# Will this change to a Trainium2 kernel pass its check?

The kernel runs 4 model parts in a row (aimv2, gmlpb, mamba370, rnnt) on the 8 cores of one Trainium2 chip. It is written with Tile and Bass and kept as a source tree under src/, which a build step joins into one file. The check builds it, runs it in the instruction-level simulator with the race detector on, and compares the outputs with a reference. The source before the change passes.

## The change

~~~diff
--- a/src/aimv2/attention.py
+++ b/src/aimv2/attention.py
@@ -9,18 +9,18 @@
 from src.common.lanes import Steps
 from src.common.pe import warm
 from src.common.section import behind, finished, section
-from src.gmlpb import dense_in
+from src.gmlpb import offset
 from src.gmlpb.position import Turn, pad, permute
 WEIGHTS = {1: "k", 2: "q", 3: "v"}
 FRONT = ("SQ0", "SQ1", "RT0", "SC0", "RT1", "T0", "SC1", "T1", "D0", "SQ2", "Wk", "D1", "RT2", "SC2", "k0a", "SQ3", "T2", "Wq", "RT3", "Ek0a",
          "D2", "q0a", "SC3", "SQ5", "T3", "Eq0a", "SQ4", "D3", "RT4", "SQ6", "SC4", "k0b", "SC5", "Ek0b", "T4", "SQ7", "q0b", "SQ8", "D4", "T5",
          "Eq0b", "RT6", "M0_0", "SC6", "D5", "SC7", "T6", "V0", "M1_0", "R0_0", "D6", "SQ9", "T7", "V1", "RT8", "M2_0", "R1_0", "V2", "D7", "SC8",
          "M3_0", "R2_0", "SC9", "T8", "R3_0", "k1", "D8", "Ek1", "T9", "D9", "M0_1", "R0_1", "V3", "M1_1", "R1_1", "EV0", "V4", "M2_1", "R2_1",
-         "V5", "M3_1", "R3_1", "k2", "Ek2", "V6", "M0_2", "R0_2", "M1_2", "R1_2", "V7", "M2_2", "R2_2", "M3_2", "R3_2", "EV1", "q1", "CL0", "CP0",
-         "Eq1")
+         "V5", "M3_1", "R3_1", "WS0", "WS1", "k2", "Ek2", "V6", "M0_2", "R0_2", "M1_2", "R1_2", "V7", "M2_2", "R2_2", "WS2", "M3_2", "R3_2", "EV1", "q1", "CL0", "CP0",
+         "WS3", "WS4", "Eq1")
 BACK = ("S0_0", "CN0", "S0_1", "B0_0", "B0_1", "M4_0", "X0_0", "R4_0", "V8", "X0_1", "M5_0", "R5_0", "V9", "S0_2", "EV2", "B0_2", "M6_0", "X0_2",
         "R6_0", "P0_0", "S0_3", "M7_0", "B0_3", "R7_0", "P0_1", "X0_3", "M4_1", "R4_1", "S0_4", "B0_4", "M5_1", "R5_1", "X0_4", "P0_2", "M6_1",
-        "R6_1", "P0_3", "M7_1", "R7_1", "P0_4", "M4_2", "R4_2", "M5_2", "R5_2", "M6_2", "R6_2", "M7_2", "R7_2", "CL1", "q2", "Eq2", "S1_0",
+        "R6_1", "P0_3", "M7_1", "R7_1", "P0_4", "M4_2", "R4_2", "M5_2", "R5_2", "M6_2", "R6_2", "M7_2", "R7_2", "CL1", "WS5", "WS6", "WS7", "q2", "Eq2", "S1_0",
         "S1_1", "CP1", "CN1", "NA0", "M8_0", "R8_0", "B1_0", "B1_1", "X1_0", "PL0", "PD0", "M9_0", "R9_0", "X1_1", "S1_2", "B1_2", "M8_1", "R8_1",
         "P1_0", "X1_2", "M9_1", "R9_1", "P1_1", "S1_3", "B1_3", "M8_2", "R8_2", "X1_3", "P1_2", "M9_2", "R9_2", "CL2", "S1_4", "B1_4", "P1_3",
         "CP2", "X1_4", "CN2", "S2_0", "P1_4", "B2_0", "X2_0", "NA1", "S2_1", "B2_1", "X2_1", "S2_2", "B2_2", "PL1", "X2_2", "PD1", "P2_0", "S2_3",
@@ -50,10 +50,10 @@
         heads.scale("v", w["v"], nc.gpsimd, k.pool)
         steps = {"SQ": norm.square, "RT": norm.root, "SC": norm.scale, "T": norm.turn, "D": norm.drain, "V": heads.values, "EV": heads.values_out,
                  "M": scores.rows, "R": scores.reduce, "CL": scores.close, "CP": scores.spread, "CN": scores.spread_out,
-                 "S": attend.score, "B": attend.bias, "X": attend.weights, "P": attend.product, "NA": attend.normalize, "PL": attend.turn, "PD": attend.place}
+                 "S": attend.score, "B": attend.bias, "X": attend.weights, "P": attend.product, "WS": lambda t: offset.row_sum(k, s, t), "NA": attend.normalize, "PL": attend.turn, "PD": attend.place}
         def run(names):
             for name in names:
-                if name[0] == "W":
+                if name in ("Wk", "Wq"):
                     heads.scale(name[1], w[name[1]], nc.vector, k.dve)
                 elif name[0] in "kq":
                     heads.project(name)
@@ -77,30 +77,33 @@
         permuted = k.pool.n
         s.need(nc.gpsimd, "SC9")
         own = own_rows(k, own_lane, pid)
-        run(BACK)
+        run(BACK[:-2])
         turn = Turn(k)
         k.pool.hold(nc.tensor, permuted)
-        turn.tiles(k.bank[0:4], 4)
-        vector_lane.hold(nc.tensor, rows)
-        s.need(nc.tensor, "PD2", "NA2")
-        vectors_at = [(row, name, third) for row, name in ((0, "gs"), (32, "bs")) for third in range(3)]
-        engines = ((nc.vector, k.dve), (nc.scalar, k.act))
-        counts = [dense_in.spread(k, row, k.bank[4 + i], third) for i, (row, _, third) in enumerate(vectors_at[:4])]
-        turned = [turn.copy(*at) for at in engines * 2]
-        spreads = [dense_in.spread_out(k, name, k.bank[4 + i], third, counts[i], *engines[i % 2]) for i, (_, name, third) in enumerate(vectors_at[:4])]
-        for lane, c in turned:
-            lane.hold(nc.tensor, c)
-        counts = [dense_in.spread(k, row, k.bank[i], third) for i, (row, _, third) in enumerate(vectors_at[4:])]
-        warm(k, k.bank[2], 1)
-        spreads += [dense_in.spread_out(k, name, k.bank[i], third, counts[i], *engines[i % 2]) for i, (_, name, third) in enumerate(vectors_at[4:])]
-        finished(k, ["gs", "bs"], *spreads[4:])
+        turn.tiles(k.bank[0:2], 4)
+        run(BACK[-2:])
+        turn.tiles(k.bank[2:4], 6)
         s.need(nc.gpsimd, "V9", "q2")
         permute(k, range(4))
+        vector_lane.hold(nc.gpsimd, rows)
+        k.pool.hold(nc.tensor, offset.diagonal(k, s))
+        s.need(nc.tensor, "PD2", "NA2")
+        engines = ((nc.vector, k.dve), (nc.scalar, k.act))
+        banks = k.bank[4:8]
+        counts = [offset.product(k, i, bank) for i, bank in enumerate(banks)]
+        turned = [turn.copy(*at) for at in engines * 2]
+        added = [offset.product_out(k, i, bank, counts[i], *engines[i % 2]) for i, bank in enumerate(banks)]
+        lane, c = turned[0]
+        lane.hold(nc.tensor, c)
+        warm(k, k.bank[0], 4)
+        finished(k, "goff", *added[2:])
+        finished(k, ["wsum", "wdiag", "prow"], (k.pe, counts[3]))
         finished(k, "wposT", *turned[2:])
         finished(k, "send1a", s.at["PD1"])
         finished(k, "send1b", s.at["PD2"])
         finished(k, "recv2", (k.pool, padded))
-        finished(k, list(vectors.PLAN), (vector_lane, rows))
+        finished(k, [n for n in vectors.PLAN if n != "bsrep"], (vector_lane, rows))
+        finished(k, "bsrep", (k.pe, counts[3]))
         finished(k, ["xo_0", "xo_1", "gm_0", "gm_1"], (own_lane, own))
         behind(k)
 
--- a/src/aimv2/dense.py
+++ b/src/aimv2/dense.py
@@ -5,7 +5,7 @@
 from src.common.dims import ACT, GELU, LN_EXP, SILU
 from src.common.section import finished, section
 from src.gmlpb import dense_in
-from src.gmlpb.loads import constants, order_positions
+from src.gmlpb.loads import constants
 from src.gmlpb.position import Turn, pad
 from src.mamba370 import weights
 ISSUE = {0: "rin1", 1: "down01", 2: "win1", 4: "win2", 5: "win0"}
@@ -48,11 +48,11 @@
         k.act(nc.scalar.activation(k["hf"][:], k["hdt"][:, 1, :], ACT.Exp))
         copied[0].hold(nc.tensor, copied[1])
         k.dve.hold(nc.tensor, ready[-2])
-        halves = [(k.bank[b], slice(256 * i, 256 * i + 256)) for i, b in enumerate((0, 4))]
-        counts = [first_sums(k, 0, bank, cols=cols, late=(gate_up.GROUPS[-1][0], ready[-1])) for bank, cols in halves]
+        pieces = [(k.bank[0], slice(0, 384)), (k.bank[4], slice(384, 512))]
+        counts = [first_sums(k, 0, bank, cols=cols, late=(gate_up.GROUPS[-1][0], ready[-1])) for bank, cols in pieces]
         sums = gate_up.later(k, 0, (k.bank[1], k.bank[2]))
-        ready = dense_in.norm_in(k, [lambda i=i, h=h: first_out(k, 0, *h, counts[i]) for i, h in enumerate(halves)], k.bank[4])
-        k.stream.issue("down11")
+        ready = dense_in.norm_in(k, [(lambda i=i, p=p: first_out(k, 0, *p, counts[i]), p[1]) for i, p in enumerate(pieces)], k.bank[4])
+        k.stream.issue("wout1")
         nc.scalar.preload_act_table_set(GELU)
         left = gate_up.later_out(k, 0, (k.bank[1], k.bank[2]), sums)
         k.io[0].hold(nc.tensor, rows)
@@ -70,7 +70,6 @@
         k.act.hold(nc.tensor, done[2])
         turn.tiles(k.bank[0:2], 2)
         sums = gate_up.later(k, 1, (k.bank[2], k.bank[4]))
-        order_positions(k)
         dense_in.gelu_first(k, counts, banks)
         gelued = k.act.n
         for _ in range(2):
--- a/src/common/vectors.py
+++ b/src/common/vectors.py
@@ -7,9 +7,9 @@
 PLAN = {
     "rows": (CONST + 3488, [ROWS, 128], BF16),
     "cols": (CONST + 1280, [128, ROWS], F32),
-    "urows": (CONST + 4032, [16, 96], BF16),
-    "ucols": (CONST + 4224, [96, 16], F32),
-    "srows": (CONST + 768, [44, 128], BF16),
+    "urows": (CONST + 4032, [18, 96], BF16),
+    "ucols": (CONST + 1152, [96, 18], F32),
+    "bsrep": (CONST + 768, [97, 192], BF16),
     "skip": (CONST + 4288, [128, 2], BF16),
     "hdt": (CONST + 4320, [128, 2, 4], BF16),
     "hf": (CONST + 4352, [128, 4], F32),
@@ -29,9 +29,11 @@
     for f in range(2):
         lane.dma(start(out=rows[lo + 4 * f:lo + 4 * f + 4, :], in_=taps[:, bass.ds(pid * 256 + 128 * f, 128)]))
         lane.dma(start(out=rows[lo + 8 + 4 * f:lo + 12 + 4 * f, :], in_=taps[:, 2048 + 128 * f:2176 + 128 * f]))
-    lane.dma(start(out=k["urows"][:], in_=ins["gmlpb_b_in0"][0:1536].rearrange("(u p) -> u p", p=96)))
-    for row, n in ((0, "g"), (32, "b")):
-        lane.dma(start(out=k["srows"][row:row + 12, :], in_=ins[f"gmlpb_{n}_s0"].rearrange("(k p) -> k p", p=128)))
+    lane.dma(start(out=k["urows"][0:16, :], in_=ins["gmlpb_b_in0"][0:1536].rearrange("(u p) -> u p", p=96)))
+    g, b = (ins[f"gmlpb_{n}_s0"][bass.ds(pid * 192, 192)] for n in "gb")
+    lane.dma(start(out=k["urows"][16:18, :], in_=g.rearrange("(q p) -> q p", p=96)))
+    lane.dma(start(out=k["bsrep"][0:96, :], in_=b.partition_broadcast(96)))
+    lane.dma(start(out=k["prow"][96:97, :], in_=ins["gmlpb_b_pos0"].rearrange("t o -> o t")))
     for h in range(4):
         out = k["skip"][64 * (h % 2):64 * (h % 2) + 64, h // 2:h // 2 + 1]
         lane.dma(start(out=out, in_=ins["mamba370_skip"][h:h + 1].partition_broadcast(64), allow_slow_non_contiguous=True))
@@ -42,6 +44,6 @@
 def turn(k, banks):
     view, c = flip(k, banks[0], k["rows"], ROWS, 1)
     flip_out(k, k["cols"][:].unsqueeze(1), view, c)
-    view, c = flip(k, banks[1], k["urows"], 16, 1, 96)
+    view, c = flip(k, banks[1], k["urows"], 18, 1, 96)
     flip_out(k, k["ucols"][:].unsqueeze(1), view, c)
 
--- a/src/gmlpb/dense_in.py
+++ b/src/gmlpb/dense_in.py
@@ -10,19 +10,10 @@
         out.append((f"win{f // 1024}", f % 1024, step))
         f, n = f + step, n - step
     return out
-def spread(k, row, bank, third):
-    for i in range(4):
-        pick = k["ident"][row:row + 12, row + 4 * third + i:row + 4 * third + i + 1].to_broadcast([12, ABC])
-        last = k.nc.tensor.matmul(bank[0:ABC, 128 * i:128 * i + 128], pick, k["srows"][row:row + 12, :], start=True, stop=True)
-    return k.pe(last)
-def spread_out(k, name, bank, third, count, engine, lane):
-    k.pe.hold(engine, count)
-    copy = engine.copy if engine is k.nc.scalar else engine.tensor_copy
-    return lane, lane(copy(k[name][:, 512 * third:512 * third + 512], bank[0:ABC, :]))
-def norm_in(k, halves, bank):
+def norm_in(k, pieces, bank):
     nc, dve, act = k.nc, k.dve, k.act
     x, st, xn = k["y0_0"], k["gstats"], k["gxn"]
-    c = moments(k, st[:, 0:2], st[:, 8:20], ((dve, add(), x[:, 256 * i:256 * i + 256]) for i, add in enumerate(halves)))
+    c = moments(k, st[:, 0:2], st[:, 8:20], ((dve, add(), x[:, cols]) for add, cols in pieces))
     act.hold(nc.vector, rstd(k, st[:, 2:3], st[:, 1:2], [(dve, c)]))
     c = dve(nc.vector.tensor_scalar(xn[:], x[:, 0:DIM], st[:, 0:1], st[:, 2:3], ALU.subtract, ALU.mult))
     dve.hold(nc.tensor, c)
@@ -51,14 +42,9 @@
     st = k["gstats"]
     return rstd(k, st[:, 2:3], st[:, 1:2], [(k.dve, ready)])
 def scale_second(k, ready):
-    nc, dve = k.nc, k.dve
-    v, vn, st = k["gv"], k["gvn"], k["gstats"]
-    k.act.hold(nc.vector, ready)
-    dve(nc.vector.tensor_scalar(vn[:], v[:], st[:, 0:1], st[:, 2:3], ALU.subtract, ALU.mult))
-    dve.hold(nc.vector)
-    dve(nc.vector.tensor_tensor(vn[:], vn[:], k["gs"][:], ALU.mult))
-    dve.hold(nc.vector)
-    return dve(nc.vector.tensor_tensor(vn[:], vn[:], k["bs"][:], ALU.add))
+    st = k["gstats"]
+    k.act.hold(k.nc.vector, ready)
+    return k.dve(k.nc.vector.tensor_scalar(k["gvn"][:], k["gv"][:], st[:, 0:1], st[:, 2:3], ALU.subtract, ALU.mult))
 def first_half(k, banks):
     nc, pe, out = k.nc, k.pe, []
     for g, (u0, cnt) in enumerate(U_GROUPS):
--- a/src/gmlpb/dense_out.py
+++ b/src/gmlpb/dense_out.py
@@ -27,7 +27,7 @@
         pe.hold(nc.vector, c)
         added = dve(nc.vector.tensor_tensor(y[:], k.bank[5][0:ABC, :], k["y0_0"][:, 0:512], ALU.add))
         finished(k, "y1", (dve, added))
-        first_sums(k, 1, k.bank[7], 9, 16)
+        first_sums(k, 1, k.bank[7], 8, 16)
         rest = Feed(rest_sums(k, k.bank[0], 0, 10))
         rest.take(1)
         sent = norm_in(k, added, k.bank[6])
--- a/src/gmlpb/loads.py
+++ b/src/gmlpb/loads.py
@@ -1,4 +1,4 @@
-from src.common.dims import A, AB, ABC, CORES, rows_a
+from src.common.dims import A, AB, ABC, rows_a
 from src.gmlpb.config import DIM, HALF, T
 ALL = slice(None)
 def _w_in(j):
@@ -20,13 +20,6 @@
 def constants(k, lane):
     ins, row, start = k.ins, k["brow"], k.nc.sync.dma_start
     lane.dma(start(out=row[32:33, :], in_=ins["gmlpb_b_in0"].unsqueeze(0)[:, HALF:2 * HALF]))
-    lane.dma(start(out=row[64:65, 768:1536], in_=ins["gmlpb_b_pos0"].rearrange("t o -> o t")))
     lane.dma(start(out=row[96:97, 0:512], in_=ins["gmlpb_b_out0"].unsqueeze(0)))
     return lane.n
-def order_positions(k):
-    row, copy = k["brow"][64:65, :], k.nc.vector.tensor_copy
-    out, src = row[:, 0:768].rearrange("o (c l) -> o c l", c=CORES), row[:, 768:1536]
-    copy(out[:, :, 0:A].rearrange("o c (i j) -> o c i j", i=10), src[:, 0:480].rearrange("o (i c j) -> o c i j", i=10, c=CORES))
-    copy(out[:, :, A:AB], src[:, 480:512].rearrange("o (c r) -> o c r", c=CORES))
-    return k.dve(copy(out[:, :, AB:ABC], src[:, 512:768].rearrange("o (c r) -> o c r", c=CORES)))
 
--- /dev/null
+++ b/src/gmlpb/offset.py
@@ -0,0 +1,28 @@
+from src.common.dims import A, AB, ABC, ACT, ALU, CORES
+from src.gmlpb.config import TILE
+def row_sum(k, s, t):
+    nc, name = k.nc, f"wp{t // 4}"
+    k.stream.ready(nc.scalar, name)
+    s.take(nc.scalar, "junk", f"WS{t}")
+    s.mark(f"WS{t}", k.act, nc.scalar.activation(k["junk"][0:ABC, 0:768], k[name][:, t % 4, :], ACT.Copy, accum_out=k["wsum"][:, t:t + 1]))
+def diagonal(k, s):
+    g, d, copy = k.nc.gpsimd, k["wdiag"], k.nc.gpsimd.tensor_copy
+    s.need(g, "WS7")
+    g.tensor_tensor(d[0:ABC], k["ident"][0:ABC, 0:ABC].unsqueeze(1).to_broadcast([ABC, CORES, ABC]), k["wsum"][:].unsqueeze(2).to_broadcast([ABC, CORES, ABC]), ALU.mult)
+    g.memset(k["bsrep"][ABC:ABC + 1, :], 1.0)
+    out, src = d[ABC:ABC + 1], k["prow"][ABC:ABC + 1, :]
+    copy(out[:, :, 0:A].rearrange("o c (i j) -> o c i j", i=10), src[:, 0:480].rearrange("o (i c j) -> o c i j", i=10, c=CORES))
+    copy(out[:, :, A:AB], src[:, 480:512].rearrange("o (c r) -> o c r", c=CORES))
+    c = k.pool(copy(out[:, :, AB:ABC], src[:, 512:768].rearrange("o (c r) -> o c r", c=CORES)))
+    for h in range(2):
+        k.stream.release(f"wp{h}", k.pool, c)
+    return c
+def product(k, i, bank):
+    q, th = divmod(i, 2)
+    return k.pe(k.nc.tensor.matmul(bank[0:ABC, 0:384], k["bsrep"][:, TILE * q:TILE * q + TILE], k["wdiag"][:, 4 * th:4 * th + 4, :], start=True, stop=True))
+def product_out(k, i, bank, count, engine, lane):
+    q, th = divmod(i, 2)
+    k.pe.hold(engine, count)
+    copy = engine.copy if engine is k.nc.scalar else engine.tensor_copy
+    return lane, lane(copy(k["goff"][:, q, 384 * th:384 * th + 384], bank[0:ABC, 0:384]))
+
--- a/src/gmlpb/plan.py
+++ b/src/gmlpb/plan.py
@@ -1,4 +1,4 @@
-from src.common.arena import EXTRA, RECV
+from src.common.arena import CONST, EXTRA, RECV
 from src.common.arena import WORK as W
 from src.common.dims import ABC, BF16, CORES, F32
 from src.gmlpb.config import DIM, HALF, T
@@ -7,8 +7,10 @@
     **{f"wpp{i}": (WPP[i], [ABC, CORES, ABC], BF16) for i in range(8)},
     "y1": (W + 15552, [ABC, DIM], BF16),
     "wposT": (W + 20480, [128, CORES, T], BF16),
-    "gs": (W + 41728, [ABC, HALF], BF16),
-    "bs": (W + 44800, [ABC, HALF], BF16),
+    "goff": (W + 41728, [ABC, 2, T], F32),
+    "wsum": (CONST + 1632, [ABC, CORES], F32),
+    "wdiag": (W + 51200, [ABC + 1, CORES, ABC], BF16),
+    "prow": (W + 52736, [128, T], BF16),
     "brow": (W + 47872, [128, HALF], BF16),
     "gxn": (W + 50976, [ABC, DIM], BF16),
     "ghT": (W + 52000, [128, 4, ABC], BF16),
--- a/src/gmlpb/spatial.py
+++ b/src/gmlpb/spatial.py
@@ -1,37 +1,34 @@
 from src.aimv2 import gate_up
 from src.aimv2.down import first_sums
-from src.common.dims import ABC
+from src.common.dims import ABC, ALU
 from src.common.section import behind, finished, section
 from src.gmlpb.config import TILE
 from src.mamba370.weights import tap_diagonals
 def spatial(k):
     nc, pe = k.nc, k.pe
     with section(k, "gmlpb_spatial"):
-        recv, wposT, one = k["recv2"], k["wposT"], k["ones"]
-        row = slice(64, 65)
+        recv, wposT = k["recv2"], k["wposT"]
         copied, started = [], False
-        tap_diagonals(k)
         for q in range(2):
             for th in range(2):
                 ps = k.bank[2 * q + th]
                 for c in range(8):
-                    mm = nc.tensor.matmul(ps[0:ABC, 0:384], recv[:, c, TILE * q:TILE * q + TILE], wposT[:, c, 384 * th:384 * th + 384], start=c == 0, stop=False)
+                    mm = nc.tensor.matmul(ps[0:ABC, 0:384], recv[:, c, TILE * q:TILE * q + TILE], wposT[:, c, 384 * th:384 * th + 384], start=c == 0, stop=c == 7)
                     if not started:
                         started = True
                         pe.hold(nc.sync, pe(mm))
-                        k.stream.issue("wout1")
-                n = pe(nc.tensor.matmul(ps[0:ABC, 0:384], one[row, 0:ABC], k["brow"][row, 384 * th:384 * th + 384], start=False, stop=True))
-                engine, lane = (nc.vector, k.dve) if th else (nc.scalar, k.act)
-                pe.hold(engine, n)
-                copy = engine.tensor_copy if th else engine.copy
-                copied.append((lane, lane(copy(k[f"send3_{q}"][:, 4 * th:4 * th + 4, :], ps[0:ABC, 0:384].rearrange("p (c t) -> p c t", c=4)))))
+                        k.stream.issue("down10")
+                pe.hold(nc.vector, pe(mm))
+                out, off = (t.rearrange("p (c t) -> p c t", c=4) for t in (ps[0:ABC, 0:384], k["goff"][:, q, 384 * th:384 * th + 384]))
+                copied.append((k.dve, k.dve(nc.vector.scalar_tensor_tensor(k[f"send3_{q}"][:, 4 * th:4 * th + 4, :], out, k["ucols"][:, 16 + q:17 + q], off, ALU.mult, ALU.add))))
         for q in range(2):
-            finished(k, f"send3_{q}", copied[2 * q], copied[2 * q + 1])
+            finished(k, f"send3_{q}", copied[2 * q + 1])
         for b in range(4):
             finished(k, f"bank{b}", (pe, pe.n), copied[b])
         behind(k)
+        tap_diagonals(k)
         sums = gate_up.later(k, 2, (k.bank[5], k.bank[6]))
         gate_up.later_out(k, 2, (k.bank[5], k.bank[6]), sums)
-        last = first_sums(k, 1, k.bank[7], 0, 9)
+        last = first_sums(k, 1, k.bank[7], 0, 8)
         finished(k, "bank7", (pe, last))
 
--- a/src/schedule.py
+++ b/src/schedule.py
@@ -11,8 +11,8 @@
 from src.rnnt.last import last
 from src.rnnt import loads as rnnt_loads
 LOADS = [*gmlpb_loads.POSITION, *aimv2_loads.FIRST[:11], mamba_loads.W_IN[0], *aimv2_loads.FIRST[11:], *mamba_loads.W_IN[1:],
-         rnnt_loads.GATES[1], *aimv2_loads.DOWN[0], *gmlpb_loads.W_IN, *aimv2_loads.DOWN[1][:2], *gmlpb_loads.W_OUT,
-         aimv2_loads.DOWN[1][2], rnnt_loads.GATES[0], *rnnt_loads.GATES[2:], *mamba_loads.W_OUT[0], *mamba_loads.W_OUT[1], *rnnt_loads.DENSE]
+         rnnt_loads.GATES[1], *aimv2_loads.DOWN[0], *gmlpb_loads.W_IN, *gmlpb_loads.W_OUT, *aimv2_loads.DOWN[1],
+         rnnt_loads.GATES[0], *rnnt_loads.GATES[2:], *mamba_loads.W_OUT[0], *mamba_loads.W_OUT[1], *rnnt_loads.DENSE]
 SLOT = [*range(13),
         0, 13, 1,
         2, 3,
@@ -21,9 +21,9 @@
         7, 0, 2,
         8, 9,
         10, 11, 12,
-        7, 2, 10,
-        13, 1, 11, 4,
-        5, 6, 8, 9, 12]
+        7, 2, 8,
+        13, 1, 9, 4,
+        5, 6, 10, 11, 12]
 def run(k):
     attention(k)
     turn = "R e S t -> S e R t"
~~~

## Review

The change replaces the tiles gs and bs by two columns of ucols and a precomputed offset tile goff, and moves weight loads between stream slots. Which files does src/ hold, so that each side of the change can be located?

~~~text
$ wc -l src/*
     1 src/NAME
    78 src/aimv2/attend.py
   105 src/aimv2/attention.py
     8 src/aimv2/config.py
    83 src/aimv2/dense.py
    34 src/aimv2/down.py
    69 src/aimv2/gate_up.py
    31 src/aimv2/loads.py
    44 src/aimv2/norm.py
    48 src/aimv2/plan.py
    61 src/aimv2/project.py
    43 src/aimv2/qkv.py
    40 src/aimv2/scores.py
   206 src/build.py
    19 src/common/arena.py
    40 src/common/consts.py
    10 src/common/dims.py
    22 src/common/exchange.py
    36 src/common/kit.py
    42 src/common/lanes.py
    15 src/common/norms.py
    39 src/common/outputs.py
    40 src/common/pe.py
    27 src/common/section.py
    44 src/common/stream.py
    46 src/common/vectors.py
     2 src/gmlpb/config.py
    83 src/gmlpb/dense_in.py
    48 src/gmlpb/dense_out.py
    31 src/gmlpb/loads.py
    25 src/gmlpb/plan.py
    30 src/gmlpb/position.py
    36 src/gmlpb/spatial.py
    26 src/main.py
     4 src/mamba370/config.py
    33 src/mamba370/link.py
    12 src/mamba370/loads.py
    52 src/mamba370/mix.py
    89 src/mamba370/own.py
    48 src/mamba370/plan.py
    48 src/mamba370/project.py
    97 src/mamba370/sequence.py
    55 src/mamba370/steps.py
    26 src/mamba370/weights.py
     3 src/rnnt/config.py
    27 src/rnnt/drive.py
    53 src/rnnt/last.py
    14 src/rnnt/loads.py
    61 src/rnnt/loop.py
    98 src/rnnt/mlp.py
    21 src/rnnt/plan.py
    43 src/schedule.py
  2296 total
~~~

The listing showed 52 files, most of them short, with src/schedule.py at 43 lines. Which loads and slots stand in LOADS and SLOT before the change, and in which order do the sections run?

~~~text
$ cat -n src/schedule.py | sed -n '1,43p'
1	from src.aimv2 import loads as aimv2_loads
2	from src.aimv2.attention import attention
3	from src.aimv2.dense import dense
4	from src.common import exchange, outputs
5	from src.common.dims import ABC
6	from src.gmlpb import loads as gmlpb_loads
7	from src.gmlpb.dense_out import dense_out
8	from src.gmlpb.spatial import spatial
9	from src.mamba370 import loads as mamba_loads
10	from src.mamba370.sequence import sequence
11	from src.rnnt.last import last
12	from src.rnnt import loads as rnnt_loads
13	LOADS = [*gmlpb_loads.POSITION, *aimv2_loads.FIRST[:11], mamba_loads.W_IN[0], *aimv2_loads.FIRST[11:], *mamba_loads.W_IN[1:],
14	         rnnt_loads.GATES[1], *aimv2_loads.DOWN[0], *gmlpb_loads.W_IN, *aimv2_loads.DOWN[1][:2], *gmlpb_loads.W_OUT,
15	         aimv2_loads.DOWN[1][2], rnnt_loads.GATES[0], *rnnt_loads.GATES[2:], *mamba_loads.W_OUT[0], *mamba_loads.W_OUT[1], *rnnt_loads.DENSE]
16	SLOT = [*range(13),
17	        0, 13, 1,
18	        2, 3,
19	        14,
20	        4, 5, 6,
21	        7, 0, 2,
22	        8, 9,
23	        10, 11, 12,
24	        7, 2, 10,
25	        13, 1, 11, 4,
26	        5, 6, 8, 9, 12]
27	def run(k):
28	    attention(k)
29	    turn = "R e S t -> S e R t"
30	    exchange.send(k, (k["recv1a"][:], k["send1a"][:], turn), (k["recv1b"][:], k["send1b"][:], turn))
31	    dense(k)
32	    exchange.send(k, (k["recv2"][0:ABC], k["gvn"][:].rearrange("p (s f) -> p s f", s=8), "R t S f -> S t R f"))
33	    spatial(k)
34	    exchange.send(k, *[(k[f"recv3_{q}"][:], k[f"send3_{q}"][:], "R f S t -> S f R t") for q in range(2)])
35	    dense_out(k)
36	    exchange.send(k, (k["recv4"][:], k["send4"][:], "R p q l -> S p R q l"))
37	    arrived = k.nc.gpsimd.tensor_copy(k["ghalf"][0:1, 0:1], k["recv4"][0:1, 0, 0, 0:1])
38	    early = outputs.gather_early(k, arrived)
39	    sequence(k)
40	    exchange.send(k, *[(k[f"recv5_{f}"][:], k[f"send5_{f}"][:], "R p S l -> S p R l") for f in range(2)])
41	    outputs.store_early(k, *early)
42	    last(k)
43	    outputs.late(k)
~~~

The listing also placed the streaming code in src/common/stream.py with 44 lines. How do issue, ready and release work, and what does an issue wait for?

~~~text
$ cat -n src/common/stream.py | sed -n '1,44p'
1	from src.common.arena import RING, SLOT, SLOTS
2	from src.common.lanes import Lane
3	from src.common.section import finished
4	class Stream:
5	    def __init__(self, k, loads, slots):
6	        self.k, self.loads, self.next = k, loads, 0
7	        self.lane = [Lane(k.tc, f"slot{s}") for s in range(SLOTS + 1)]
8	        self.slot = {load[0]: s for load, s in zip(loads, slots, strict=True)}
9	        self.holder, self.freed = {}, set()
10	        self.credit, self.arrival = {}, {}
11	        k.lanes += self.lane
12	        k.loose |= set(self.lane)
13	    def restart(self):
14	        self.credit, self.arrival = {}, {}
15	    def take(self, engine):
16	        name, shape, _ = self.loads[self.next]
17	        s = self.slot[name]
18	        old = self.holder.get(s)
19	        assert old is None or old in self.freed, f"{name} would overwrite {old}, which is still in use"
20	        for lane, count in self.credit.pop(s, ()):
21	            lane.hold(engine, count)
22	        self.holder[s] = name
23	        self.next += 1
24	        return self.k.place(name, RING + SLOT * s, shape)
25	    def issue(self, upto):
26	        k = self.k
27	        while upto not in self.holder.values() or self.holder[self.slot[upto]] != upto:
28	            name, _, parts = self.loads[self.next]
29	            t, lane = self.take(k.nc.sync), self.lane[self.slot[name]]
30	            for where, src in parts(k):
31	                lane.dma(k.nc.sync.dma_start(out=t[where], in_=src))
32	            self.arrival[name] = lane.n
33	            finished(k, name, (lane, lane.n))
34	    def ready(self, engine, *names):
35	        for name in names:
36	            if name in self.arrival:
37	                self.lane[self.slot[name]].hold(engine, self.arrival[name])
38	    def release(self, name, lane, count, last=True):
39	        s = self.slot[name]
40	        arrived = [(self.lane[s], self.arrival[name])] if name in self.arrival else []
41	        finished(self.k, name, *arrived, (lane, count))
42	        if last:
43	            self.credit[s] = ((lane, count),)
44	            self.freed.add(name)
~~~

src/common/stream.py showed that take() holds only the last release credit of a slot and asserts that the old holder is freed. What is the attention section before the change up to run(BACK), in particular the orders around permuted and rows?

~~~text
$ cat -n src/aimv2/attention.py | sed -n '1,80p'
1	from src.aimv2.attend import Attend
2	from src.aimv2.config import TILES
3	from src.aimv2.loads import gain, own_rows, qkv_weight, x_tile
4	from src.aimv2.norm import Norm
5	from src.aimv2.qkv import Heads
6	from src.aimv2.scores import Scores
7	from src.common import consts, vectors
8	from src.common.dims import LN_EXP
9	from src.common.lanes import Steps
10	from src.common.pe import warm
11	from src.common.section import behind, finished, section
12	from src.gmlpb import dense_in
13	from src.gmlpb.position import Turn, pad, permute
14	WEIGHTS = {1: "k", 2: "q", 3: "v"}
15	FRONT = ("SQ0", "SQ1", "RT0", "SC0", "RT1", "T0", "SC1", "T1", "D0", "SQ2", "Wk", "D1", "RT2", "SC2", "k0a", "SQ3", "T2", "Wq", "RT3", "Ek0a",
16	         "D2", "q0a", "SC3", "SQ5", "T3", "Eq0a", "SQ4", "D3", "RT4", "SQ6", "SC4", "k0b", "SC5", "Ek0b", "T4", "SQ7", "q0b", "SQ8", "D4", "T5",
17	         "Eq0b", "RT6", "M0_0", "SC6", "D5", "SC7", "T6", "V0", "M1_0", "R0_0", "D6", "SQ9", "T7", "V1", "RT8", "M2_0", "R1_0", "V2", "D7", "SC8",
18	         "M3_0", "R2_0", "SC9", "T8", "R3_0", "k1", "D8", "Ek1", "T9", "D9", "M0_1", "R0_1", "V3", "M1_1", "R1_1", "EV0", "V4", "M2_1", "R2_1",
19	         "V5", "M3_1", "R3_1", "k2", "Ek2", "V6", "M0_2", "R0_2", "M1_2", "R1_2", "V7", "M2_2", "R2_2", "M3_2", "R3_2", "EV1", "q1", "CL0", "CP0",
20	         "Eq1")
21	BACK = ("S0_0", "CN0", "S0_1", "B0_0", "B0_1", "M4_0", "X0_0", "R4_0", "V8", "X0_1", "M5_0", "R5_0", "V9", "S0_2", "EV2", "B0_2", "M6_0", "X0_2",
22	        "R6_0", "P0_0", "S0_3", "M7_0", "B0_3", "R7_0", "P0_1", "X0_3", "M4_1", "R4_1", "S0_4", "B0_4", "M5_1", "R5_1", "X0_4", "P0_2", "M6_1",
23	        "R6_1", "P0_3", "M7_1", "R7_1", "P0_4", "M4_2", "R4_2", "M5_2", "R5_2", "M6_2", "R6_2", "M7_2", "R7_2", "CL1", "q2", "Eq2", "S1_0",
24	        "S1_1", "CP1", "CN1", "NA0", "M8_0", "R8_0", "B1_0", "B1_1", "X1_0", "PL0", "PD0", "M9_0", "R9_0", "X1_1", "S1_2", "B1_2", "M8_1", "R8_1",
25	        "P1_0", "X1_2", "M9_1", "R9_1", "P1_1", "S1_3", "B1_3", "M8_2", "R8_2", "X1_3", "P1_2", "M9_2", "R9_2", "CL2", "S1_4", "B1_4", "P1_3",
26	        "CP2", "X1_4", "CN2", "S2_0", "P1_4", "B2_0", "X2_0", "NA1", "S2_1", "B2_1", "X2_1", "S2_2", "B2_2", "PL1", "X2_2", "PD1", "P2_0", "S2_3",
27	        "B2_3", "P2_1", "X2_3", "S2_4", "B2_4", "P2_2", "X2_4", "P2_3", "P2_4", "NA2", "PL2", "PD2")
28	def attention(k):
29	    nc = k.nc
30	    with section(k, "aimv2_attention"):
31	        s = Steps(k)
32	        norm, heads, scores = Norm(k, s), Heads(k, s), Scores(k, s, (6, 7))
33	        attend = Attend(k, s, scores)
34	        nc.scalar.preload_act_table_set(LN_EXP)
35	        ready = consts.first(k)
36	        ga, w, own_lane, vector_lane = k.io[TILES], dict(zip("kqv", k.io[TILES + 1:TILES + 4])), k.io[TILES + 4], k.io[TILES + 5]
37	        for i in range(TILES):
38	            x_tile(k, i)
39	            if i == 0:
40	                gain(k, ga)
41	            if i in WEIGHTS:
42	                qkv_weight(k, WEIGHTS[i], w[WEIGHTS[i]])
43	        k.stream.issue("gate4")
44	        k.pool.hold(nc.tensor, ready)
45	        k.pool.hold(nc.scalar, ready)
46	        k.pool.hold(nc.vector, ready)
47	        warm(k, k.bank[7], 8)
48	        ga.hold(nc.gpsimd)
49	        s.mark("ga", k.pool, nc.gpsimd.tensor_copy(k["ga"][:], k["garows"][:]))
50	        heads.scale("v", w["v"], nc.gpsimd, k.pool)
51	        steps = {"SQ": norm.square, "RT": norm.root, "SC": norm.scale, "T": norm.turn, "D": norm.drain, "V": heads.values, "EV": heads.values_out,
52	                 "M": scores.rows, "R": scores.reduce, "CL": scores.close, "CP": scores.spread, "CN": scores.spread_out,
53	                 "S": attend.score, "B": attend.bias, "X": attend.weights, "P": attend.product, "NA": attend.normalize, "PL": attend.turn, "PD": attend.place}
54	        def run(names):
55	            for name in names:
56	                if name[0] == "W":
57	                    heads.scale(name[1], w[name[1]], nc.vector, k.dve)
58	                elif name[0] in "kq":
59	                    heads.project(name)
60	                elif name[0:2] in ("Ek", "Eq"):
61	                    heads.project_out(name[1:])
62	                else:
63	                    kind = name.rstrip("0123456789_")
64	                    steps[kind](*[int(n) for n in name[len(kind):].split("_")])
65	        pid = nc.gpsimd.partition_id()
66	        rows = vectors.load(k, vector_lane, pid)
67	        run(FRONT)
68	        s.need(nc.gpsimd, "SQ7")
69	        k.pool.hold(nc.gpsimd)
70	        k.pool(nc.gpsimd.memset(k["v"][:, :, 128:129], 1.0))
71	        k.pool.hold(nc.tensor)
72	        consts.rest(k)
73	        k.pool.hold(nc.gpsimd)
74	        padded = pad(k, nc.gpsimd, k.pool, "recv2")
75	        k.pool.hold(nc.gpsimd)
76	        permute(k, range(4, 8))
77	        permuted = k.pool.n
78	        s.need(nc.gpsimd, "SC9")
79	        own = own_rows(k, own_lane, pid)
80	        run(BACK)
~~~

The schedule and stream files leave open how counts are kept. How do Lane, hold, dma and Steps with take, mark and need work?

~~~text
$ cat -n src/common/lanes.py | sed -n '1,42p'
1	class Lane:
2	    def __init__(self, tc, name):
3	        self.sem, self.n, self.seen = tc.alloc_semaphore(name), 0, {}
4	    def restart(self):
5	        self.n, self.seen = 0, {}
6	    def __call__(self, inst, by=1):
7	        inst.then_inc(self.sem, by)
8	        self.n += by
9	        return self.n
10	    def dma(self, inst):
11	        return self(inst, 16)
12	    def hold(self, engine, count=None):
13	        count = self.n if count is None else count
14	        if count > self.seen.get(engine.engine, 0):
15	            engine.wait_ge(self.sem, count)
16	            self.seen[engine.engine] = count
17	class Ring:
18	    def __init__(self, items):
19	        self.items, self.turn = list(items), -1
20	        self.credit = [None] * len(self.items)
21	    def take(self, *engines):
22	        self.turn += 1
23	        credit = self.credit[self.turn % len(self.items)]
24	        for lane, count in credit or ():
25	            for engine in engines:
26	                lane.hold(engine, count)
27	        return self.items[self.turn % len(self.items)]
28	    def give(self, *credit):
29	        self.credit[self.turn % len(self.items)] = credit
30	class Steps:
31	    def __init__(self, k):
32	        self.k, self.at, self.reader = k, {}, {}
33	    def need(self, engine, *names):
34	        for name in names:
35	            lane, count = self.at[name]
36	            lane.hold(engine, count)
37	    def mark(self, name, lane, inst):
38	        self.at[name] = (lane, lane(inst))
39	    def take(self, engine, buffer, reader):
40	        if buffer in self.reader:
41	            self.need(engine, self.reader[buffer])
42	        self.reader[buffer] = reader
~~~

The diff moves ucols to CONST + 1152 and adds bsrep at CONST + 768. What do PLAN and the loads of the vectors file look like before the change?

~~~text
$ cat -n src/common/vectors.py | sed -n '1,46p'
1	import concourse.bass as bass
2	from src.common.arena import CONST
3	from src.common.dims import BF16, F32, SEQ
4	from src.common.pe import flip, flip_out
5	FIRST = {"gmlpb_g_a0": 0, "gmlpb_b_a0": 4, "mamba370_g_a": 8, "mamba370_g_o": 16, "taps": 32, "rnnt_g_m": 48, "rnnt_b_m": 52, "rnnt_b_mup": 56, "rnnt_b_in": 72, "rnnt_b_o": 84}
6	ROWS = 88
7	PLAN = {
8	    "rows": (CONST + 3488, [ROWS, 128], BF16),
9	    "cols": (CONST + 1280, [128, ROWS], F32),
10	    "urows": (CONST + 4032, [16, 96], BF16),
11	    "ucols": (CONST + 4224, [96, 16], F32),
12	    "srows": (CONST + 768, [44, 128], BF16),
13	    "skip": (CONST + 4288, [128, 2], BF16),
14	    "hdt": (CONST + 4320, [128, 2, 4], BF16),
15	    "hf": (CONST + 4352, [128, 4], F32),
16	    "h0": (CONST + 1664, [SEQ, 512], BF16),
17	    "ghalf": (CONST + 4640, [128, 4], F32),
18	}
19	def column(k, name, n):
20	    return k["cols"][:, FIRST[name]:FIRST[name] + n]
21	def load(k, lane, pid):
22	    nc, ins, rows = k.nc, k.ins, k["rows"]
23	    start = nc.gpsimd.dma_start
24	    for name, lo in FIRST.items():
25	        if name != "taps":
26	            src = ins[name].rearrange("(k p) -> k p", p=128)
27	            lane.dma(start(out=rows[lo:lo + src.shape[0], :], in_=src))
28	    taps, lo = ins["mamba370_taps"], FIRST["taps"]
29	    for f in range(2):
30	        lane.dma(start(out=rows[lo + 4 * f:lo + 4 * f + 4, :], in_=taps[:, bass.ds(pid * 256 + 128 * f, 128)]))
31	        lane.dma(start(out=rows[lo + 8 + 4 * f:lo + 12 + 4 * f, :], in_=taps[:, 2048 + 128 * f:2176 + 128 * f]))
32	    lane.dma(start(out=k["urows"][:], in_=ins["gmlpb_b_in0"][0:1536].rearrange("(u p) -> u p", p=96)))
33	    for row, n in ((0, "g"), (32, "b")):
34	        lane.dma(start(out=k["srows"][row:row + 12, :], in_=ins[f"gmlpb_{n}_s0"].rearrange("(k p) -> k p", p=128)))
35	    for h in range(4):
36	        out = k["skip"][64 * (h % 2):64 * (h % 2) + 64, h // 2:h // 2 + 1]
37	        lane.dma(start(out=out, in_=ins["mamba370_skip"][h:h + 1].partition_broadcast(64), allow_slow_non_contiguous=True))
38	    for i, n in enumerate(("dt_bias", "a_log")):
39	        lane.dma(start(out=k["hdt"][:, i, :], in_=ins[f"mamba370_{n}"].partition_broadcast(128)))
40	    lane.dma(start(out=k["h0"][:], in_=ins["rnnt_h0"]))
41	    return lane.n
42	def turn(k, banks):
43	    view, c = flip(k, banks[0], k["rows"], ROWS, 1)
44	    flip_out(k, k["cols"][:].unsqueeze(1), view, c)
45	    view, c = flip(k, banks[1], k["urows"], 16, 1, 96)
46	    flip_out(k, k["ucols"][:].unsqueeze(1), view, c)
~~~

The aimv2 tiles share WORK with goff, wdiag and prow. At which offsets do the aimv2 tiles lie, in particular junk?

~~~text
$ cat -n src/aimv2/plan.py | sed -n '1,48p'
1	from src.aimv2.config import DIM, T, TILES
2	from src.common.arena import CONST, EXTRA, RECV
3	from src.common.arena import WORK as W
4	from src.common.dims import ABC, BF16, D, F32, OWN
5	XN, PT = 4, 8
6	PLAN = {
7	    "hT": (W, [128, 8, T], BF16),
8	    "wqkv": (W + 20480, [128, 3, 8, 128], BF16),
9	    "qT": (W + 26624, [128, T], BF16),
10	    "kT": (W + 29184, [128, T], BF16),
11	    "v": (W + 31744, [128, 10, 132], BF16),
12	    "garows": (W + 34400, [128, 8], BF16),
13	    "ga": (W + 34400 + 256, [128, 8], F32),
14	    "stats1": (W + 34688, [128, 2, 16], F32),
15	    "junk": (W + 34816, [128, DIM], BF16),
16	    "squares": (W + 31744, [128, DIM], BF16),
17	    **{f"xn{i}": (W + 36864 + 2048 * i, [128, DIM], BF16) for i in range(XN)},
18	    **{f"xt{i}": (W + 45056 + 2048 * i, [128, DIM], BF16) for i in range(TILES)},
19	    **{f"pT{i}": (W + 38912 + 1024 * i, [128, 512], BF16) for i in range(PT)},
20	    "diag": (W + 47104, [128, 4, 128], BF16),
21	    "nmb0": (W + 48128, [128, 512], BF16),
22	    "nmb1": (W + 49152, [128, 512], BF16),
23	    "mixn": (W + 50176, [128, 4, 128], BF16),
24	    "send1a": (RECV + 14848, [128, 8, ABC], BF16),
25	    "send1b": (EXTRA + 6144, [128, 8, D], BF16),
26	    "mx": (CONST + 5216, [128, 10, 4], F32),
27	    "nm": (CONST + 5376, [128, 10], F32),
28	    "rinv": (CONST + 5440, [128, 12], F32),
29	    "recv1a": (RECV, [128, 8, ABC], BF16),
30	    "recv1b": (RECV + 1536, [128, 8, D], BF16),
31	    "x1_0": (W, [ABC, DIM], F32),
32	    "x1_1": (W + 4096, [128, 512], F32),
33	    "h2_0": (W + 6144, [ABC, DIM], BF16),
34	    "h2_1": (W + 8192, [128, 512], BF16),
35	    "h2T": (W + 9216, [128, 8, OWN], BF16),
36	    "y0_0": (W + 12352, [ABC, DIM], BF16),
37	    "y0_1": (W + 14400, [128, 512], BF16),
38	    "stats2": (W + 15424, [128, 16], F32),
39	    "hid": (W + 32768, [128, 22, OWN], BF16),
40	    "sg0": (W + 39808, [128, 3, OWN], BF16),
41	    "sg1": (W + 40768, [128, 3, OWN], BF16),
42	    "dth": (W + 15488, [128, 5, D], BF16),
43	    "dpart": (W + 55968, [128, 5, D], F32),
44	    "xo_0": (W + 59136, [ABC, DIM], BF16),
45	    "xo_1": (W + 61184, [128, 512], BF16),
46	    "gm_0": (W + 62208, [ABC, DIM], BF16),
47	    "gm_1": (W + 64256, [128, 512], BF16),
48	}
~~~

Placement read so far: xt3 begins at W+51200 and xt4 at W+53248, each 2048 bytes, so prow (W+52736, 1536 bytes) crosses both. The pre-change load order puts vectors.load before run(FRONT). Another hazard is the stream slot order. How does x_tile write xt3 and xt4, and on which queue and lane?

~~~text
$ cat -n src/aimv2/loads.py | sed -n '1,31p'
1	import concourse.bass as bass
2	from src.common.dims import A, AB, ABC, B, C, D
3	ALL = slice(None)
4	def _cols(name, lo, n, k0=0, k1=1024):
5	    return lambda k: [(ALL, k.ins[name][k0:k1, lo:lo + n].rearrange("(k p) n -> p k n", p=128))]
6	def _two(lo, n):
7	    return lambda k: [((ALL, i), k.ins[f"aimv2_w_{m}"][:, lo:lo + n].rearrange("(k p) n -> p k n", p=128)) for i, m in enumerate(("gate", "up"))]
8	def _down(n, j, cnt):
9	    return lambda k: [((ALL, slice(0, cnt)), k.ins["aimv2_w_down"][1024 * j:1024 * j + 128 * cnt, 512 * n:512 * n + 512].rearrange("(k p) n -> p k n", p=128))]
10	FIRST = [(f"wo{j}", [128, 4, 1024], _cols("aimv2_w_o", 0, 1024, 512 * j, 512 * j + 512)) for j in range(2)]
11	for _j in range(5):
12	    FIRST += [(f"{m}{_j}", [128, 8, 512], _cols(f"aimv2_w_{m}", 512 * _j, 512)) for m in ("gate", "up")]
13	FIRST += [("gu5", [128, 2, 8, 256], _two(2560, 256))]
14	DOWN = [[(f"down{n}{j}", [128, 8, 512], _down(n, j, cnt)) for j, cnt in enumerate((8, 8, 6))] for n in range(2)]
15	def x_tile(k, i):
16	    k.io[i].dma(k.nc.sync.dma_start(out=k[f"xt{i}"][:], in_=k.ins["aimv2_x"][128 * i:128 * i + 128, :]))
17	def gain(k, lane):
18	    lane.dma(k.nc.sync.dma_start(out=k["garows"][:], in_=k.ins["aimv2_g_a"].rearrange("(p k) -> p k", k=8)))
19	def qkv_weight(k, n, lane):
20	    lane.dma(k.nc.sync.dma_start(out=k["wqkv"][:, "qkv".index(n)], in_=k.ins[f"aimv2_w_{n}"].rearrange("(p k) n -> p k n", k=8)))
21	def own_rows(k, lane, pid):
22	    nc, x, g = k.nc, k.ins["aimv2_x"], k.ins["aimv2_g_m"]
23	    abc, d = k["xo_0"], k["xo_1"]
24	    lane.dma(nc.gpsimd.dma_start(out=abc[0:A, :], in_=x[0:480, :].rearrange("(i r) f -> i r f", i=10)[:, bass.ds(pid * 6, 6), :]))
25	    for out, lo, hi, n in ((abc[A:AB, :], 480, 512, B), (abc[AB:ABC, :], 512, 768, C)):
26	        lane.dma(nc.gpsimd.dma_start(out=out, in_=x[lo:hi, :][bass.ds(pid * n, n), :]))
27	    for n in range(2):
28	        lane.dma(nc.gpsimd.dma_start(out=d[D * n:D * n + D, :], in_=x[768:1280, 512 * n:512 * n + 512][bass.ds(pid * D, D), :]))
29	        lane.dma(nc.gpsimd.dma_start(out=k["gm_1"][D * n:D * n + D, :], in_=g[512 * n:512 * n + 512].partition_broadcast(D)))
30	    lane.dma(nc.gpsimd.dma_start(out=k["gm_0"][:], in_=g.partition_broadcast(ABC)))
31	    return lane.n
~~~

The same overlap concerns the readers. Which engines read the xt tiles in square and scale?

~~~text
$ cat -n src/aimv2/norm.py | sed -n '1,44p'
1	from src.aimv2.plan import XN
2	from src.common.dims import ACT, ALU, BF16
3	from src.common.norms import rstd
4	ON_DVE = (1, 4, 7)
5	ON_ACT = (5, 7, 9)
6	ROOTS = {0: 1, 1: 2, 2: 3, 3: 4, 4: 6, 6: 8, 8: 10}
7	class Norm:
8	    def __init__(self, k, s):
9	        self.k, self.s = k, s
10	    def square(self, i):
11	        k, s, nc, xt, out = self.k, self.s, self.k.nc, self.k[f"xt{i}"], self.k["stats1"][:, 0, i:i + 1]
12	        if i in ON_DVE:
13	            k.io[i].hold(nc.vector)
14	            s.take(nc.vector, "squares", f"SQ{i}")
15	            s.mark(f"SQ{i}", k.dve, nc.vector.scalar_tensor_tensor(k["squares"][:], xt[:], 1 / 1024, xt[:], ALU.mult, ALU.mult, accum_out=out))
16	        else:
17	            k.io[i].hold(nc.scalar)
18	            s.take(nc.scalar, "junk", f"SQ{i}")
19	            s.mark(f"SQ{i}", k.act, nc.scalar.activation(k["junk"][:], xt[:], ACT.Square, scale=1 / 32, accum_out=out))
20	    def root(self, i):
21	        k, s, hi = self.k, self.s, ROOTS[i]
22	        c = rstd(k, k["stats1"][:, 1, i:hi], k["stats1"][:, 0, i:hi], [s.at[f"SQ{t}"] for t in range(i, hi)])
23	        s.at.update({f"RT{t}": (k.act, c) for t in range(i, hi)})
24	    def scale(self, i):
25	        k, s, nc = self.k, self.s, self.k.nc
26	        s.need(nc.vector, f"RT{i}")
27	        k.io[i].hold(nc.vector)
28	        s.take(nc.vector, f"xn{i % XN}", f"T{i}")
29	        s.mark(f"SC{i}", k.dve, nc.vector.tensor_scalar(k[f"xn{i % XN}"][:], k[f"xt{i}"][:], k["stats1"][:, 1, i:i + 1], None, ALU.mult))
30	    def turn(self, i):
31	        k, s, nc = self.k, self.s, self.k.nc
32	        s.need(nc.tensor, f"SC{i}")
33	        s.take(nc.tensor, i % 2, f"D{i}")
34	        ps = k.bank[i % 2][:].bitcast(BF16).rearrange("p (k n) -> p k n", k=8)
35	        src = k[f"xn{i % XN}"][:].rearrange("r (p k) -> r k p", k=8)
36	        for t in range(8):
37	            last = nc.tensor.transpose(ps[:, t, :], src[:, t, :], k["ident"][:])
38	        s.mark(f"T{i}", k.pe, last)
39	    def drain(self, i):
40	        k, s, nc = self.k, self.s, self.k.nc
41	        out, ps = k["hT"][:, :, 128 * i:128 * i + 128], k.bank[i % 2][:].bitcast(BF16).rearrange("p (k n) -> p k n", k=8)
42	        engine, lane, copy = (nc.scalar, k.act, nc.scalar.copy) if i in ON_ACT else (nc.vector, k.dve, nc.vector.tensor_copy)
43	        s.need(engine, f"T{i}")
44	        s.mark(f"D{i}", lane, copy(out, ps))
~~~

gpsimd runs heads.scale for v before vectors.load. What does Heads.scale wait for on gpsimd?

~~~text
$ cat -n src/aimv2/qkv.py | sed -n '1,43p'
1	from src.aimv2.config import CHUNKS, VTILES
2	from src.common.dims import ALU
3	BANK = {"k0a": 2, "q0a": 3, "k0b": 2, "q0b": 3, "k1": 2, "k2": 3, "q1": 2, "q2": 6}
4	VBANK = (4, 5, 4)
5	class Heads:
6	    def __init__(self, k, s):
7	        self.k, self.s = k, s
8	    def scale(self, w, lane, engine, mine):
9	        k, s, t = self.k, self.s, self.k["wqkv"][:, "qkv".index(w)]
10	        lane.hold(engine)
11	        s.need(engine, "ga")
12	        if engine is k.nc.vector:
13	            last = engine.tensor_tensor(t, t, k["ga"][:].unsqueeze(2).to_broadcast([128, 8, 128]), ALU.mult)
14	        else:
15	            for kt in range(8):
16	                last = engine.tensor_scalar(t[:, kt], t[:, kt], k["ga"][:, kt:kt + 1], None, ALU.mult)
17	        s.mark("W" + w, mine, last)
18	    def project(self, name):
19	        k, s, nc, (c0, n) = self.k, self.s, self.k.nc, CHUNKS[name[1:]]
20	        s.need(nc.tensor, "W" + name[0], *[f"D{i}" for i in range(c0 // 128, (c0 + n) // 128)])
21	        s.take(nc.tensor, BANK[name], "E" + name)
22	        for kt in range(8):
23	            last = nc.tensor.matmul(k.bank[BANK[name]][:, 0:n], k["wqkv"][:, "qkv".index(name[0]), kt, :], k["hT"][:, kt, c0:c0 + n], start=kt == 0, stop=kt == 7)
24	        s.mark(name, k.pe, last)
25	    def project_out(self, name):
26	        k, s, nc, (c0, n) = self.k, self.s, self.k.nc, CHUNKS[name[1:]]
27	        s.need(nc.scalar, name)
28	        s.mark("E" + name, k.act, nc.scalar.copy(k[name[0] + "T"][:, c0:c0 + n], k.bank[BANK[name]][:, 0:n]))
29	    def values(self, i):
30	        k, s, nc, g = self.k, self.s, self.k.nc, i // 4
31	        bank, at = k.bank[VBANK[g]], 128 * (i % 4)
32	        s.need(nc.tensor, "Wv", f"D{i}")
33	        if i % 4 == 0:
34	            s.take(nc.tensor, VBANK[g], f"EV{g}")
35	        for kt in range(8):
36	            last = nc.tensor.matmul(bank[:, at:at + 128], k["hT"][:, kt, 128 * i:128 * i + 128], k["wqkv"][:, 2, kt, :], start=kt == 0, stop=kt == 7)
37	        s.mark(f"V{i}", k.pe, last)
38	    def values_out(self, g):
39	        k, s, nc, (r0, cnt) = self.k, self.s, self.k.nc, VTILES[g]
40	        s.need(nc.scalar, f"V{r0 + cnt - 1}")
41	        s.mark(f"EV{g}", k.act, nc.scalar.copy(k["v"][:, r0:r0 + cnt, 0:128], k.bank[VBANK[g]][:, 0:128 * cnt].rearrange("p (r e) -> p r e", e=128)))
42	def chunk(w, tile):
43	    return f"E{w}{next(c for c, (c0, n) in CHUNKS.items() if c0 <= 128 * tile < c0 + n)}"
~~~

xt3 covers W+51200 to W+53248 on all 128 rows and its readers run in FRONT after vectors.load; gpsimd waited before it for garows and the v weight. The new slot order may meet a holder not freed. When are groups freed in the dense section?

~~~text
$ cat -n src/aimv2/dense.py | sed -n '1,80p'
1	from src.aimv2 import gate_up
2	from src.aimv2.down import first_out, first_sums
3	from src.aimv2.project import Own
4	from src.common import vectors
5	from src.common.dims import ACT, GELU, LN_EXP, SILU
6	from src.common.section import finished, section
7	from src.gmlpb import dense_in
8	from src.gmlpb.loads import constants, order_positions
9	from src.gmlpb.position import Turn, pad
10	from src.mamba370 import weights
11	ISSUE = {0: "rin1", 1: "down01", 2: "win1", 4: "win2", 5: "win0"}
12	def dense(k):
13	    nc = k.nc
14	    with section(k, "aimv2_dense"):
15	        own, turn = Own(k), Turn(k)
16	        rows = constants(k, k.io[0])
17	        k.stream.issue("gu5")
18	        own.last_sums()
19	        own.sums(0)
20	        own.last_root()
21	        c = own.sums(1)
22	        k.pe.hold(nc.sync, c)
23	        k.stream.issue("wpg")
24	        ready = [own.last_turn(k.bank[6])]
25	        own.root()
26	        turn.tiles(k.bank[4:6], 0)
27	        for lane, c in ready:
28	            lane.hold(nc.tensor, c)
29	        gate_up.ahead(k, 0, (k.bank[0], k.bank[1]))
30	        ready += own.turn((k.bank[7], k.bank[6]))
31	        gate_up.ahead(k, 1, (k.bank[2], k.bank[3]))
32	        k.stream.take(nc.vector)
33	        nc.scalar.preload_act_table_set(SILU)
34	        for _ in range(2):
35	            copied = turn.copy(nc.scalar, k.act)
36	        def behind(g):
37	            if g == 0:
38	                vectors.turn(k, k.bank[6:8])
39	                pad(k, nc.vector, k.dve, "wposT")
40	            if g in ISSUE:
41	                k.stream.issue(ISSUE[g])
42	            if g == 1:
43	                weights.halves(k)
44	            if 2 <= g <= 4:
45	                weights.fold(k, g - 2)
46	        ready = gate_up.gate_up(k, ready, behind)
47	        nc.scalar.preload_act_table_set(LN_EXP)
48	        k.act(nc.scalar.activation(k["hf"][:], k["hdt"][:, 1, :], ACT.Exp))
49	        copied[0].hold(nc.tensor, copied[1])
50	        k.dve.hold(nc.tensor, ready[-2])
51	        halves = [(k.bank[b], slice(256 * i, 256 * i + 256)) for i, b in enumerate((0, 4))]
52	        counts = [first_sums(k, 0, bank, cols=cols, late=(gate_up.GROUPS[-1][0], ready[-1])) for bank, cols in halves]
53	        sums = gate_up.later(k, 0, (k.bank[1], k.bank[2]))
54	        ready = dense_in.norm_in(k, [lambda i=i, h=h: first_out(k, 0, *h, counts[i]) for i, h in enumerate(halves)], k.bank[4])
55	        k.stream.issue("down11")
56	        nc.scalar.preload_act_table_set(GELU)
57	        left = gate_up.later_out(k, 0, (k.bank[1], k.bank[2]), sums)
58	        k.io[0].hold(nc.tensor, rows)
59	        k.io[0].hold(nc.vector, rows)
60	        done = dense_in.second_half(k, ready, [k.bank[b] for b in (0, 4, 1)], left)
61	        nc.scalar.preload_act_table_set(LN_EXP)
62	        c = dense_in.norm_second(k, done)
63	        ready = dense_in.rstd_second(k, c)
64	        send = dense_in.scale_second(k, ready)
65	        finished(k, "gvn", (k.dve, send))
66	        nc.scalar.preload_act_table_set(GELU)
67	        banks = [k.bank[b] for b in (3, 6, 7, 5)]
68	        k.act.hold(nc.tensor, done[0])
69	        counts = dense_in.first_half(k, banks)
70	        k.act.hold(nc.tensor, done[2])
71	        turn.tiles(k.bank[0:2], 2)
72	        sums = gate_up.later(k, 1, (k.bank[2], k.bank[4]))
73	        order_positions(k)
74	        dense_in.gelu_first(k, counts, banks)
75	        gelued = k.act.n
76	        for _ in range(2):
77	            turned = turn.copy(nc.vector, k.dve)
78	        last = k.pe.n
79	        end = gate_up.later_out(k, 1, (k.bank[2], k.bank[4]), sums)
80	        finished(k, "wposT", turned)
~~~

The slots 8 to 12 now hold wout0, wout1 and the down1 pieces. Which groups of gate and up weights are released by which step of gate_up?

~~~text
$ cat -n src/aimv2/gate_up.py | sed -n '1,69p'
1	from src.common.dims import ABC, ACT, ALU, D, OWN
2	from src.common.lanes import Ring
3	AHEAD = [(0, 3), (3, 3)]
4	WHOLE = [(6, 2)]
5	PART = [(8, 5), (13, 5), (18, 4)]
6	GROUPS = AHEAD + WHOLE + PART
7	LATER = [(8, 4), (12, 5), (17, 5)]
8	FIRST, LAST, ALL = (0, ABC), (ABC, D), (0, OWN)
9	def _weight(k, which, f):
10	    if f < 20:
11	        name = f"{('gate', 'up')[which]}{f // 4}"
12	        return name, k[name][:, :, 128 * (f % 4):128 * (f % 4) + 128]
13	    return "gu5", k["gu5"][:, which, :, 128 * (f - 20):128 * (f - 20) + 128]
14	def _sums(k, pair, tiles, tokens, width, free=True):
15	    (f0, cnt), (t0, n) = tiles, tokens
16	    for f in range(f0, f0 + cnt):
17	        counts = []
18	        for which in range(2):
19	            name, w = _weight(k, which, f)
20	            k.stream.ready(k.nc.tensor, name)
21	            at = width * (f - f0) + (t0 if width == OWN else 0)
22	            for kt in range(8):
23	                last = k.nc.tensor.matmul(pair[which][:, at:at + n], w[:, kt, :], k["h2T"][:, kt, t0:t0 + n], start=kt == 0, stop=kt == 7)
24	            if f == f0 + cnt - 1 or f % 4 == 3:
25	                counts.append(k.pe(last))
26	        if free and (f % 4 == 3 or f == 21):
27	            for m in ("gate", "up") if f < 20 else ():
28	                k.stream.release(f"{m}{f // 4}", k.pe, k.pe.n)
29	            if f == 21:
30	                k.stream.release("gu5", k.pe, k.pe.n)
31	    return counts
32	def ahead(k, g, pair):
33	    _sums(k, pair, AHEAD[g], LAST, OWN, False)
34	def later(k, g, pair):
35	    return _sums(k, pair, LATER[g], LAST, D)
36	def later_out(k, g, pair, counts):
37	    nc, (f0, cnt) = k.nc, LATER[g]
38	    view = [p[:, 0:D * cnt].rearrange("p (i t) -> p i t", t=D) for p in pair]
39	    th, part = k["dth"][:, 0:cnt], k["dpart"][:, 0:cnt]
40	    k.pe.hold(nc.scalar, counts[0])
41	    k.dve.hold(nc.scalar)
42	    c = k.act(nc.scalar.activation(th, view[0], ACT.Tanh, scale=0.5))
43	    k.act.hold(nc.vector, c)
44	    k.dve(nc.vector.scalar_tensor_tensor(part, th, 1.0, view[0], ALU.add, ALU.mult))
45	    k.pe.hold(nc.vector, counts[1])
46	    k.dve.hold(nc.vector)
47	    return k.dve(nc.vector.scalar_tensor_tensor(k["hid"][:, f0:f0 + cnt, ABC:OWN], part, 0.5, view[1], ALU.mult, ALU.mult))
48	def gate_up(k, ready, behind):
49	    nc, act, dve, hid = k.nc, k.act, k.dve, k["hid"]
50	    banks = Ring([(k.bank[2 * i], k.bank[2 * i + 1]) for i in range(2)])
51	    for lane, c in ready:
52	        lane.hold(nc.tensor, c)
53	    sg_read = {}
54	    for g, (f0, cnt) in enumerate(GROUPS):
55	        pair = banks.take(nc.tensor)
56	        tokens, width = (FIRST, OWN) if g < 2 else (ALL, OWN) if g < 3 else (FIRST, ABC)
57	        read = _sums(k, pair, (f0, cnt), tokens, width, g < 3)
58	        sg = k[f"sg{g % 2}"][:].rearrange("p i t -> p (i t)")[:, 0:width * cnt].rearrange("p (i t) -> p i t", t=width)
59	        view = [p[:, 0:width * cnt].rearrange("p (i t) -> p i t", t=width) for p in pair]
60	        k.pe.hold(nc.scalar, read[0])
61	        if g >= 2:
62	            dve.hold(nc.scalar, sg_read[g - 2])
63	        c = act(nc.scalar.activation(sg, view[0], ACT.Silu))
64	        act.hold(nc.vector, c)
65	        k.pe.hold(nc.vector, read[1])
66	        sg_read[g] = dve(nc.vector.tensor_tensor(hid[:, f0:f0 + cnt, 0:width], sg, view[1], ALU.mult))
67	        banks.give((act, c), (dve, sg_read[g]))
68	        behind(g)
69	    return [sg_read[g] for g in range(len(GROUPS))]
~~~

The slot order closes: later(0) frees gate2 and up2 before wout1, later(1) frees gate3 and up3 before down10. The prow overlap stays open in the changed code. Does the run report that race?

## Verdict

1. The change adds prow at W+52736, 1536 bytes per row (T=768, BF16), so up to W+54272. Its row 96 is filled by a gpsimd DMA in vectors.load.
2. aimv2/plan.py line 18 puts xt3 at W+51200..53248 and xt4 at W+53248..55296, on 128 rows. prow row 96 covers the last 512 bytes of xt3 and the first 1024 of xt4.
3. Before, b_pos0 went to brow in dense, a later section, and vectors.load wrote only CONST tiles. attention.py makes gpsimd wait for SC9 (line 78) before own_rows overwrites x tiles.
4. Now vectors.load (line 66) stands before run(FRONT) and that wait. Ahead of it gpsimd waits for garows and the v weight, on other lanes than io3 and io4. The sync DMAs of xt3 and xt4 count on io3 and io4, and the reads in SQ3, SQ4 (scalar, vector) and SC3, SC4 (vector) wait on those lanes, not on vector_lane. Nothing orders the prow write with those reads. This likely fires.
5. Closed: wdiag (W+51200..52736) is written after SC9 and WS7; goff ends at W+47872, where brow begins; bsrep, ucols, cols, wsum and h0 lie without overlap in CONST; wout0, wout1, down10, down11 and down12 take slots freed by later(0), later(1) and later(2).
6. Open, weighed low: slots of sequence and last, not read.

Forecast: data race.

## The check

~~~text
tile_stack_aimv2_gmlpb_mamba370_rnnt.py: 51 modules, 2151 lines
E   concourse.bass_interp.WorkerRaceCondition: Worker process crashed during simulation: 1 (exit code 1), 2 (exit code 1), 3 (exit code 1), 4 (exit code 1), 5 (exit code 1), 6 (exit code 1), 7 (exit code 1), 8 (exit code 1)
E   Worker 1 raised bass_rust.RaceCondition: Single-core race (core 0)
E   WRITE(timed_kernel/prow_217) without proper synchronization with prior op READ(timed_kernel/xt3_121) which is DVE instruction #10, but this WRITE is only synchronized with DVE instructions through #0. The current op is SDMA packets on SWDGE queue 0 (qPoolDynamic) engines 0,1,2,3,4,5,6,7,8,9,10,11,12,13,14,15 (#16 on engine 0).
E   Prior Instruction I-331 : DVE TensorScalarPtr wait:S[io3]>=16 out=[dt.bfloat16@timed_kernel/xn3_330_set:[[1024, 128], [1, 1024]]] in=[dt.bfloat16@timed_kernel/xt3_121_set:[[1024, 128], [1, 1024]], dt.float32@timed_kernel/stats1_229_set+19:[[32, 128], [1, 1]]] op0=AluOpType.mult reverse0=False op1=AluOpType.bypass reverse1=False apply_transpose=False is_tensor_scalar_addr=False is_scalar_tensor_tensor=False is_tensor_tensor_scan=False negate_second_output=False  update:S[dve]++1 layer=timed_kernel
E   Current Instruction I-218 :  PL DMACopy out=[dt.bfloat16@timed_kernel/prow_217_set+73728:[[768, 1], [48, 16], [1, 48]]] in=[dt.bfloat16@gmlpb_b_pos0_set:[[48, 16], [1, 1], [1, 48]]] queue=qPoolDynamic mode=Copy oob_is_err=True cce_op=AluOpType.bypass single_packet=False ant_dge_precooked=False  update:S[io15]+=16 layer=timed_kernel
E   Prior READ AP: PhysicalAccessPattern(ap=[[1024, 128], [1, 1024]], offset=0, dtype=dt.bfloat16, dynamic_ap_info=None, memref='timed_kernel/xt3_121', memsetref='timed_kernel/xt3_121_set', shape_register=None, bass_ap=None)
E   Current WRITE AP: PhysicalAccessPattern(ap=[[768, 1], [48, 16], [1, 48]], offset=73728, dtype=dt.bfloat16, dynamic_ap_info=None, memref='timed_kernel/prow_217', memsetref='timed_kernel/prow_217_set', shape_register=None, bass_ap=None)
E   Shadow view of prior READ:14
E   Shadow view of current WRITE:166
E   Prior Instruction Traceback:
E     File "test_sim_stack_aimv2_gmlpb_mamba370_rnnt.py", line 1161, in test_tile_stack_aimv2_gmlpb_mamba370_rnnt
E       _rtest()
E     File "test_sim_stack_aimv2_gmlpb_mamba370_rnnt.py", line 867, in test_tile_stack_aimv2_gmlpb_mamba370_rnnt
E       _ret = tile_stack_aimv2_gmlpb_mamba370_rnnt_kernel(tc, ins, outs)
E     File "src/main.py:26, in tile_stack_aimv2_gmlpb_mamba370_rnnt_kernel
E       schedule__run(k)
E     File "src/schedule.py:28, in schedule__run
E       aimv2_attention__attention(k)
E     File "src/aimv2/attention.py:67, in aimv2_attention__attention
E       run(aimv2_attention__FRONT)
E     File "src/aimv2/attention.py:64, in run
E       steps[kind](*[int(n) for n in name[len(kind):].split("_")])
E     File "src/aimv2/norm.py:29, in scale
E       s.mark(f"SC{i}", k.dve, nc.vector.tensor_scalar(k[f"xn{i % aimv2_plan__XN}"][:], k[f"xt{i}"][:], k["stats1"][:, 1, i:i + 1], None, common_dims__ALU.mult))
E   Current Instruction Traceback:
E     File "test_sim_stack_aimv2_gmlpb_mamba370_rnnt.py", line 1161, in test_tile_stack_aimv2_gmlpb_mamba370_rnnt
E       _rtest()
E     File "test_sim_stack_aimv2_gmlpb_mamba370_rnnt.py", line 867, in test_tile_stack_aimv2_gmlpb_mamba370_rnnt
E       _ret = tile_stack_aimv2_gmlpb_mamba370_rnnt_kernel(tc, ins, outs)
E     File "src/main.py:26, in tile_stack_aimv2_gmlpb_mamba370_rnnt_kernel
E       schedule__run(k)
E     File "src/schedule.py:28, in schedule__run
E       aimv2_attention__attention(k)
E     File "src/aimv2/attention.py:66, in aimv2_attention__attention
E       rows = common_vectors__load(k, vector_lane, pid)
E     File "src/common/vectors.py:36, in common_vectors__load
E       lane.dma(start(out=k["prow"][96:97, :], in_=ins["gmlpb_b_pos0"].rearrange("t o -> o t")))
E   caused by RuntimeError: in instruction I-218: OpDebugInfo(OpDebugInfoData { op_name: None, tensorizer_id: None, filename: Some("tile_stack_aimv2_gmlpb_mamba370_rnnt.py"), lineno: Some(363), bass_funcname: Some("common_vectors__load"), kernel_name: Some("test_tile_stack_aimv2_gmlpb_mamba370_rnnt:timed_kernel"), 
E   (The other workers' errors are in this exception's `raised`, and on stderr.)
1 failed
~~~

## Finding the cause

The check reported a data race between the prow DMA (I-218) and SC3 on xt3. The spatial section now calls tap_diagonals after behind(). Which engine and lane does tap_diagonals use, and which tile does it write?

~~~text
$ cat -n src/mamba370/weights.py | sed -n '1,26p'
1	from src.common.dims import ALU
2	from src.common.vectors import column
3	def halves(k):
4	    taps = column(k, "taps", 16)
5	    k.dve.hold(k.nc.vector)
6	    k.dve(k.nc.vector.tensor_scalar(taps, taps, 0.5, None, ALU.mult))
7	    k.dve(k.nc.vector.tensor_scalar(k["ghalf"][:], column(k, "mamba370_g_a", 8)[:, 4:8], 0.5, None, ALU.mult))
8	def fold(k, part):
9	    nc, dve, wf, cols = k.nc, k.dve, k["wf"], column(k, "mamba370_g_a", 8)
10	    name, src, n = ("wpg", k["wpg"], 260) if part == 2 else ("wzv", k["wzv"][:, part], 256)
11	    k.stream.ready(nc.vector, name)
12	    lo, g, half = 256 * part, k["ghalf"][:] if part == 0 else cols[:, 4:8], (0.5, ALU.mult) if part == 0 else (None,)
13	    for kt in range(4):
14	        last = nc.vector.tensor_scalar(wf[:, kt, lo:lo + n], src[:, kt, 0:n], cols[:, kt:kt + 1], half[0], ALU.mult, *half[1:])
15	    dve(last)
16	    dve.hold(nc.vector)
17	    for kt in range(4):
18	        last = nc.vector.scalar_tensor_tensor(wf[:, kt, lo:lo + n], src[:, kt + 4, 0:n], g[:, kt:kt + 1], wf[:, kt, lo:lo + n], ALU.mult, ALU.add)
19	    k.stream.release(name, dve, dve(last), last=part > 0)
20	def tap_diagonals(k):
21	    nc = k.nc
22	    for j in range(16):
23	        last = nc.vector.tensor_scalar(k["dtap"][:, j, :], k["ident"][:], column(k, "taps", 16)[:, j:j + 1], None, ALU.mult)
24	    for f in range(2):
25	        last = nc.vector.tensor_scalar(k["dskip"][:, f, :], k["ident"][:], k["skip"][:, f:f + 1], None, ALU.mult)
26	    k.dve(last)
~~~

Loading prow after SC9 needs a single full count for its lane; where do vector_lane, own_lane, rows and prow stand in src/ now?

~~~text
$ grep -rnE 'vector_lane|own_lane|"prow"|rows = ' src
src/aimv2/dense.py:16:        rows = constants(k, k.io[0])
src/aimv2/attention.py:36:        ga, w, own_lane, vector_lane = k.io[TILES], dict(zip("kqv", k.io[TILES + 1:TILES + 4])), k.io[TILES + 4], k.io[TILES + 5]
src/aimv2/attention.py:66:        rows = vectors.load(k, vector_lane, pid)
src/aimv2/attention.py:79:        own = own_rows(k, own_lane, pid)
src/aimv2/attention.py:88:        vector_lane.hold(nc.gpsimd, rows)
src/aimv2/attention.py:100:        finished(k, ["wsum", "wdiag", "prow"], (k.pe, counts[3]))
src/aimv2/attention.py:105:        finished(k, [n for n in vectors.PLAN if n != "bsrep"], (vector_lane, rows))
src/aimv2/attention.py:107:        finished(k, ["xo_0", "xo_1", "gm_0", "gm_1"], (own_lane, own))
src/common/vectors.py:22:    nc, ins, rows = k.nc, k.ins, k["rows"]
src/common/vectors.py:36:    lane.dma(start(out=k["prow"][96:97, :], in_=ins["gmlpb_b_pos0"].rearrange("t o -> o t")))
src/gmlpb/plan.py:13:    "prow": (W + 52736, [128, T], BF16),
src/gmlpb/offset.py:13:    out, src = d[ABC:ABC + 1], k["prow"][ABC:ABC + 1, :]
src/gmlpb/loads.py:11:            rows = w[480:512, :] if n == 4 else w[512:768, :]
src/mamba370/sequence.py:19:        rows = biases(k, k.io[0])
~~~

The lane count may be shared with scores work. Do the scores steps wait on an io lane?

~~~text
$ cat -n src/aimv2/scores.py | sed -n '1,40p'
1	from src.aimv2.config import BLOCKS
2	from src.aimv2.qkv import chunk
3	from src.common.dims import ALU, AX
4	class Scores:
5	    def __init__(self, k, s, banks):
6	        self.k, self.s, self.banks, self.turn, self.bank = k, s, banks, 0, {}
7	    def take(self, name, reader):
8	        b = self.bank[name] = self.banks[self.turn % 2]
9	        self.turn += 1
10	        self.s.take(self.k.nc.tensor, b, reader)
11	        return self.k.bank[b]
12	    def rows(self, t, j):
13	        k, s, nc, (c0, n) = self.k, self.s, self.k.nc, BLOCKS[j]
14	        s.need(nc.tensor, chunk("q", t), *sorted({chunk("k", r) for r in range(c0 // 128, (c0 + n) // 128)}))
15	        bank = self.take(f"M{t}_{j}", f"R{t}_{j}")
16	        s.mark(f"M{t}_{j}", k.pe, nc.tensor.matmul(bank[:, 0:n], k["qT"][:, 128 * t:128 * t + 128], k["kT"][:, c0:c0 + n], start=True, stop=True))
17	    def reduce(self, t, j):
18	        k, s, n = self.k, self.s, BLOCKS[j][1]
19	        s.need(k.nc.vector, f"M{t}_{j}")
20	        s.mark(f"R{t}_{j}", k.dve, k.nc.vector.tensor_reduce(k["mx"][:, t, j:j + 1], k.bank[self.bank[f"M{t}_{j}"]][:, 0:n], AX.X, ALU.max))
21	    def close(self, b):
22	        k, s, nc, (c0, n) = self.k, self.s, self.k.nc, BLOCKS[b]
23	        t0, cnt = c0 // 128, n // 128
24	        s.need(nc.vector, *[f"R{t}_{j}" for t in range(t0, t0 + cnt) for j in range(3)])
25	        k.dve(nc.vector.tensor_reduce(k["nm"][:, t0:t0 + cnt], k["mx"][:, t0:t0 + cnt, 0:3], AX.X, ALU.max, negate=True))
26	        k.dve.hold(nc.vector)
27	        s.take(nc.vector, "diag", f"CP{b}")
28	        for t in range(cnt):
29	            last = nc.vector.tensor_scalar(k["diag"][:, t, :], k["ident"][:], k["nm"][:, t0 + t:t0 + t + 1], None, ALU.mult)
30	        s.mark(f"CL{b}", k.dve, last)
31	    def spread(self, b):
32	        k, s, cnt = self.k, self.s, BLOCKS[b][1] // 128
33	        s.need(k.nc.tensor, f"CL{b}")
34	        bank = self.take(f"CP{b}", f"CN{b}")
35	        s.mark(f"CP{b}", k.pe, k.nc.tensor.matmul(bank[:, 0:128 * cnt], k["ones"][:], k["diag"][:, 0:cnt, :], start=True, stop=True))
36	    def spread_out(self, b):
37	        k, s, n = self.k, self.s, BLOCKS[b][1]
38	        s.need(k.nc.scalar, f"CP{b}")
39	        s.take(k.nc.scalar, f"nmb{b % 2}", f"B{b}_4")
40	        s.mark(f"CN{b}", k.act, k.nc.scalar.copy(k[f"nmb{b % 2}"][:, 0:n], k.bank[self.bank[f"CP{b}"]][:, 0:n]))
~~~

weights.py showed that tap_diagonals runs on nc.vector with the dve lane. The grep listed rows at attention.py lines 66, 88 and 105, and scores.py shows no wait on an io lane. The patch moves the prow load behind SC9 and takes the lane's full count there. Does the check then pass?

The message names the write of prow by the gpsimd DMA I-218 (vectors.py line 36) against SC3, the vector read of xt3, and says the write is ordered with vector instructions through #0 alone. prow lies at W+52736..54272, over the end of xt3 (W+51200..53248) and the start of xt4 (W+53248..55296). attention.py line 66 starts that DMA before run(FRONT), where SQ and SC read the x tiles; the wait for SC9 that guards such overwrites stands at line 78. The change set it off by adding the prow load to vectors.load and placing the tile over x tiles. The patch puts the DMA behind the wait for SC9, which comes after the rstd steps of the squares. The count rows is taken after it, for the uses at lines 88 and 105.

~~~diff
--- a/src/aimv2/attention.py
+++ b/src/aimv2/attention.py
@@ -63,7 +63,7 @@
                     kind = name.rstrip("0123456789_")
                     steps[kind](*[int(n) for n in name[len(kind):].split("_")])
         pid = nc.gpsimd.partition_id()
-        rows = vectors.load(k, vector_lane, pid)
+        vectors.load(k, vector_lane, pid)
         run(FRONT)
         s.need(nc.gpsimd, "SQ7")
         k.pool.hold(nc.gpsimd)
@@ -76,6 +76,7 @@
         permute(k, range(4, 8))
         permuted = k.pool.n
         s.need(nc.gpsimd, "SC9")
+        rows = vectors.positions(k, vector_lane)
         own = own_rows(k, own_lane, pid)
         run(BACK[:-2])
         turn = Turn(k)
--- a/src/common/vectors.py
+++ b/src/common/vectors.py
@@ -33,14 +33,14 @@
     g, b = (ins[f"gmlpb_{n}_s0"][bass.ds(pid * 192, 192)] for n in "gb")
     lane.dma(start(out=k["urows"][16:18, :], in_=g.rearrange("(q p) -> q p", p=96)))
     lane.dma(start(out=k["bsrep"][0:96, :], in_=b.partition_broadcast(96)))
-    lane.dma(start(out=k["prow"][96:97, :], in_=ins["gmlpb_b_pos0"].rearrange("t o -> o t")))
     for h in range(4):
         out = k["skip"][64 * (h % 2):64 * (h % 2) + 64, h // 2:h // 2 + 1]
         lane.dma(start(out=out, in_=ins["mamba370_skip"][h:h + 1].partition_broadcast(64), allow_slow_non_contiguous=True))
     for i, n in enumerate(("dt_bias", "a_log")):
         lane.dma(start(out=k["hdt"][:, i, :], in_=ins[f"mamba370_{n}"].partition_broadcast(128)))
     lane.dma(start(out=k["h0"][:], in_=ins["rnnt_h0"]))
-    return lane.n
+def positions(k, lane):
+    return lane.dma(k.nc.gpsimd.dma_start(out=k["prow"][96:97, :], in_=k.ins["gmlpb_b_pos0"].rearrange("t o -> o t")))
 def turn(k, banks):
     view, c = flip(k, banks[0], k["rows"], ROWS, 1)
     flip_out(k, k["cols"][:].unsqueeze(1), view, c)
~~~

The race on prow and xt3 should disappear, since the DMA starts after SC9 on gpsimd, and the check likely passes. The remaining doubt is code not read, such as the mamba370 placements against the moved tap_diagonals, and the tolerance of the outputs.

~~~text
tile_stack_aimv2_gmlpb_mamba370_rnnt.py: 51 modules, 2152 lines
E   concourse.bass_interp.WorkerRaceCondition: Worker process crashed during simulation: 1 (exit code 1), 2 (exit code 1), 3 (exit code 1), 4 (exit code 1), 5 (exit code 1), 6 (exit code 1), 7 (exit code 1)
E   Worker 1 raised bass_rust.RaceCondition: Single-core race (core 0)
E   WRITE(timed_kernel/dtap_2470) without proper synchronization with prior op READ(timed_kernel/goff_1223) which is DVE instruction #157, but this WRITE is only synchronized with DVE instructions through #156.
E   Prior Instruction I-2436 : DVE TensorScalarPtr wait:S[DMAHOSTGEN0_88]>=16 out=[dt.bfloat16@timed_kernel/send3_0_2435_set:[[768, 96], [1, 384]]] in=[dt.float32@bank0_set:[[512, 96], [1, 384]], dt.float32@timed_kernel/ucols_1577_set+16:[[18, 96], [1, 1]], dt.float32@timed_kernel/goff_1223_set:[[1536, 96], [1, 384]]] op0=AluOpType.mult reverse0=False op1=AluOpType.add reverse1=False apply_transpose=False is_tensor_scalar_addr=False is_scalar_tensor_tensor=True is_tensor_tensor_scan=False negate_second_output=False  update:S[dve]++1 layer=timed_kernel
E   Current Instruction I-2471 : DVE TensorScalarPtr out=[dt.bfloat16@timed_kernel/dtap_2470_set:[[2048, 128], [1, 128]]] in=[dt.bfloat16@timed_kernel/ident_103_set:[[128, 128], [1, 128]], dt.float32@timed_kernel/cols_1573_set+32:[[88, 128], [1, 1]]] op0=AluOpType.mult reverse0=False op1=AluOpType.bypass reverse1=False apply_transpose=False is_tensor_scalar_addr=False is_scalar_tensor_tensor=False is_tensor_tensor_scan=False negate_second_output=False  layer=timed_kernel
E   Prior READ AP: PhysicalAccessPattern(ap=[[1536, 96], [1, 384]], offset=0, dtype=dt.float32, dynamic_ap_info=None, memref='timed_kernel/goff_1223', memsetref='timed_kernel/goff_1223_set', shape_register=None, bass_ap=None)
E   Current WRITE AP: PhysicalAccessPattern(ap=[[2048, 128], [1, 128]], offset=0, dtype=dt.bfloat16, dynamic_ap_info=None, memref='timed_kernel/dtap_2470', memsetref='timed_kernel/dtap_2470_set', shape_register=None, bass_ap=None)
E   Shadow view of prior READ:700
E   Shadow view of current WRITE:456
E   Prior Instruction Traceback:
E     File "test_sim_stack_aimv2_gmlpb_mamba370_rnnt.py", line 1161, in test_tile_stack_aimv2_gmlpb_mamba370_rnnt
E       _rtest()
E     File "test_sim_stack_aimv2_gmlpb_mamba370_rnnt.py", line 867, in test_tile_stack_aimv2_gmlpb_mamba370_rnnt
E       _ret = tile_stack_aimv2_gmlpb_mamba370_rnnt_kernel(tc, ins, outs)
E     File "src/main.py:26, in tile_stack_aimv2_gmlpb_mamba370_rnnt_kernel
E       schedule__run(k)
E     File "src/schedule.py:33, in schedule__run
E       gmlpb_spatial__spatial(k)
E     File "src/gmlpb/spatial.py:23, in gmlpb_spatial__spatial
E       copied.append((k.dve, k.dve(nc.vector.scalar_tensor_tensor(k[f"send3_{q}"][:, 4 * th:4 * th + 4, :], out, k["ucols"][:, 16 + q:17 + q], off, common_dims__ALU.mult, common_dims__ALU.add))))
E   Current Instruction Traceback:
E     File "test_sim_stack_aimv2_gmlpb_mamba370_rnnt.py", line 1161, in test_tile_stack_aimv2_gmlpb_mamba370_rnnt
E       _rtest()
E     File "test_sim_stack_aimv2_gmlpb_mamba370_rnnt.py", line 867, in test_tile_stack_aimv2_gmlpb_mamba370_rnnt
E       _ret = tile_stack_aimv2_gmlpb_mamba370_rnnt_kernel(tc, ins, outs)
E     File "src/main.py:26, in tile_stack_aimv2_gmlpb_mamba370_rnnt_kernel
E       schedule__run(k)
E     File "src/schedule.py:33, in schedule__run
E       gmlpb_spatial__spatial(k)
E     File "src/gmlpb/spatial.py:29, in gmlpb_spatial__spatial
E       mamba370_weights__tap_diagonals(k)
E     File "src/mamba370/weights.py:23, in mamba370_weights__tap_diagonals
E       last = nc.vector.tensor_scalar(k["dtap"][:, j, :], k["ident"][:], common_vectors__column(k, "taps", 16)[:, j:j + 1], None, common_dims__ALU.mult)
E   caused by RuntimeError: in instruction I-2471: OpDebugInfo(OpDebugInfoData { op_name: None, tensorizer_id: None, filename: Some("tile_stack_aimv2_gmlpb_mamba370_rnnt.py"), lineno: Some(1194), bass_funcname: Some("mamba370_weights__tap_diagonals"), kernel_name: Some("test_tile_stack_aimv2_gmlpb_mamba370_rnnt:timed_kernel"), 
E   (The other workers' errors are in this exception's `raised`, and on stderr.)
1 failed
~~~

The race on prow is gone; the output now names dtap written by tap_diagonals over goff, read by DVE instruction #157. Where do dtap and dskip lie?

~~~text
$ cat -n src/mamba370/plan.py | sed -n '1,48p'
1	from src.common.arena import CONST, EXTRA, RECV
2	from src.common.arena import WORK as W
3	from src.common.dims import AB, BF16, CORES, F32
4	from src.mamba370.config import DIM, T
5	PLAN = {
6	    "dtap": (W + 41728, [128, 16, 128], BF16),
7	    "dskip": (W + 45824, [128, 2, 128], BF16),
8	    "hn": (W + 16896, [AB, 512], BF16),
9	    "mjunk": (W + 17920, [AB, 512], BF16),
10	    "send4": (W + 18944, [128, 4, AB], BF16),
11	    "mstats": (W + 64896, [128, 8], F32),
12	    "recv4": (RECV + 8704, [128, CORES, 4, AB], BF16),
13	    "mhT": (W + 20448, [128, 4, T], BF16),
14	    "pre": (W + 24544, [128, 4, 516], BF16),
15	    "u": (W + 28672, [128, 4, T], BF16),
16	    "zs": (W + 9728, [128, 2, T], BF16),
17	    **{n: (CONST + 2688 + 64 * i, [128, 4, 4], F32) for i, n in enumerate(("xb", "ab", "da", "runp"))},
18	    "parts": (CONST + 3744, [128, 4, 12], BF16),
19	    "runt": (CONST + 3840, [128, 4, 4], F32),
20	    "run3": (W + 47872, [12, T], BF16),
21	    "runc": (W + 51968, [128, 4, 4], F32),
22	    "dtc": (W + 52032, [128, 4, 4], F32),
23	    "vd": (W + 52096, [128, 4, 4, 64], BF16),
24	    "gt": (W + 54144, [128, 1280], BF16),
25	    "fd0": (W + 56704, [128, 1280], BF16),
26	    "fd1": (W + 16896, [128, 1280], BF16),
27	    "lt0": (W + 59264, [128, 1280], BF16),
28	    "lt1": (W + 61824, [128, 1280], BF16),
29	    "dg0": (W + 6144, [128, 4, 128], F32),
30	    "dg1": (W + 49920, [128, 4, 128], F32),
31	    "th0": (W, [128, T], BF16),
32	    "th1": (W + 1024, [128, T], BF16),
33	    "th2": (W + 2048, [128, T], BF16),
34	    "th3": (W + 3072, [128, T], BF16),
35	    "send5_0": (EXTRA + 6144, [128, CORES, AB], BF16),
36	    "send5_1": (EXTRA + 7168, [128, CORES, AB], BF16),
37	    "recv5_0": (RECV + 12800, [128, CORES, AB], BF16),
38	    "recv5_1": (RECV + 13824, [128, CORES, AB], BF16),
39	    "mg": (W + 24576, [128, 2, CORES, AB], BF16),
40	    "sq": (W + 26624, [128, 2, CORES, AB], BF16),
41	    "y2": (W + 22528, [AB, DIM], BF16),
42	    "y1T": (W + 19712, [128, 4, AB], BF16),
43	    "mrs": (W + 28672, [128, AB], F32),
44	    "mpart": (W + 28928, [128, 4, AB], F32),
45	    "y2T0": (W + 29952, [128, 4, AB], BF16),
46	    "mcol": (W + 30464, [128, 1], F32),
47	    "mdiag": (W + 30528, [128, AB], F32),
48	}
~~~

How do the lines around tap_diagonals in the changed spatial section look, and which vector work stands before it?

~~~text
$ cat -n src/gmlpb/spatial.py | sed -n '1,34p'
1	from src.aimv2 import gate_up
2	from src.aimv2.down import first_sums
3	from src.common.dims import ABC, ALU
4	from src.common.section import behind, finished, section
5	from src.gmlpb.config import TILE
6	from src.mamba370.weights import tap_diagonals
7	def spatial(k):
8	    nc, pe = k.nc, k.pe
9	    with section(k, "gmlpb_spatial"):
10	        recv, wposT = k["recv2"], k["wposT"]
11	        copied, started = [], False
12	        for q in range(2):
13	            for th in range(2):
14	                ps = k.bank[2 * q + th]
15	                for c in range(8):
16	                    mm = nc.tensor.matmul(ps[0:ABC, 0:384], recv[:, c, TILE * q:TILE * q + TILE], wposT[:, c, 384 * th:384 * th + 384], start=c == 0, stop=c == 7)
17	                    if not started:
18	                        started = True
19	                        pe.hold(nc.sync, pe(mm))
20	                        k.stream.issue("down10")
21	                pe.hold(nc.vector, pe(mm))
22	                out, off = (t.rearrange("p (c t) -> p c t", c=4) for t in (ps[0:ABC, 0:384], k["goff"][:, q, 384 * th:384 * th + 384]))
23	                copied.append((k.dve, k.dve(nc.vector.scalar_tensor_tensor(k[f"send3_{q}"][:, 4 * th:4 * th + 4, :], out, k["ucols"][:, 16 + q:17 + q], off, ALU.mult, ALU.add))))
24	        for q in range(2):
25	            finished(k, f"send3_{q}", copied[2 * q + 1])
26	        for b in range(4):
27	            finished(k, f"bank{b}", (pe, pe.n), copied[b])
28	        behind(k)
29	        tap_diagonals(k)
30	        sums = gate_up.later(k, 2, (k.bank[5], k.bank[6]))
31	        gate_up.later_out(k, 2, (k.bank[5], k.bank[6]), sums)
32	        last = first_sums(k, 1, k.bank[7], 0, 8)
33	        finished(k, "bank7", (pe, last))
~~~

mamba370/plan.py placed dtap at W+41728, the offset of goff, and dskip at W+45824 inside it. spatial.py reads goff at lines 22 and 23 and calls tap_diagonals at line 29 without a dve wait between. Does one dve wait on the last of these reads let the check pass?

The message names the write of dtap by tap_diagonals (weights.py line 23) against the read of goff at spatial.py line 23, DVE instruction #157, while the write is ordered through #156. dtap begins at W+41728, where goff begins, and dskip (W+45824..46336) lies inside goff too, which reaches W+47872. The change moved tap_diagonals behind the goff reads at line 29, so program order on the vector engine is right, but no wait on the dve semaphore stands between line 23 and line 29. Before the change tap_diagonals stood first in the section and the tiles at that place were gs and bs, read in dense. The patch waits for the last count in copied; dtap's tail and dskip reach into the second half of goff, up to W+46336, where the bytes of the fourth read begin.

~~~diff
--- a/src/gmlpb/spatial.py
+++ b/src/gmlpb/spatial.py
@@ -26,6 +26,7 @@
         for b in range(4):
             finished(k, f"bank{b}", (pe, pe.n), copied[b])
         behind(k)
+        k.dve.hold(nc.vector, copied[-1][1])
         tap_diagonals(k)
         sums = gate_up.later(k, 2, (k.bank[5], k.bank[6]))
         gate_up.later_out(k, 2, (k.bank[5], k.bank[6]), sums)
~~~

The vector engine waits for the fourth goff read before the first dtap write, so this race should disappear. The check likely passes; a further overlap in code not read, or the output tolerance, could still show.

~~~text
tile_stack_aimv2_gmlpb_mamba370_rnnt.py: 51 modules, 2153 lines
Relative error of output 0 in the simulator: 3.362e-03
Relative error of output 1 in the simulator: 5.265e-03
Relative error of output 2 in the simulator: 7.069e-03
Relative error of output 3 in the simulator: 8.317e-03
1 passed
~~~

The fix was run again with one part left out at a time (lines of the changed kernel):
- src/aimv2/attention.py:66: not needed, the check passes without it.
- src/aimv2/attention.py:79: needed; without it: E   AssertionError: done= takes {(semaphore, value): [tiles]}: TypeError: 'NoneType' object cannot be interpreted as an integer
- src/common/vectors.py:36: needed; without it: E   concourse.bass_interp.WorkerRaceCondition: Worker process crashed during simulation: 1 (exit code 1), 2 (exit code 1), 3 (exit code 1), 4 (exit code 1), 5 (exit code 1), 6 (exit code 1), 7 (exit c
- src/common/vectors.py:43: needed; without it: 
- src/gmlpb/spatial.py:29: needed; without it: E   concourse.bass_interp.WorkerRaceCondition: Worker process crashed during simulation: 1 (exit code 1), 2 (exit code 1), 3 (exit code 1), 4 (exit code 1), 5 (exit code 1), 6 (exit code 1), 7 (exit c

What is left of the fix, which passes:

~~~diff
--- a/src/aimv2/attention.py
+++ b/src/aimv2/attention.py
@@ -76,6 +76,7 @@
         permute(k, range(4, 8))
         permuted = k.pool.n
         s.need(nc.gpsimd, "SC9")
+        rows = vectors.positions(k, vector_lane)
         own = own_rows(k, own_lane, pid)
         run(BACK[:-2])
         turn = Turn(k)
--- a/src/common/vectors.py
+++ b/src/common/vectors.py
@@ -33,14 +33,14 @@
     g, b = (ins[f"gmlpb_{n}_s0"][bass.ds(pid * 192, 192)] for n in "gb")
     lane.dma(start(out=k["urows"][16:18, :], in_=g.rearrange("(q p) -> q p", p=96)))
     lane.dma(start(out=k["bsrep"][0:96, :], in_=b.partition_broadcast(96)))
-    lane.dma(start(out=k["prow"][96:97, :], in_=ins["gmlpb_b_pos0"].rearrange("t o -> o t")))
     for h in range(4):
         out = k["skip"][64 * (h % 2):64 * (h % 2) + 64, h // 2:h // 2 + 1]
         lane.dma(start(out=out, in_=ins["mamba370_skip"][h:h + 1].partition_broadcast(64), allow_slow_non_contiguous=True))
     for i, n in enumerate(("dt_bias", "a_log")):
         lane.dma(start(out=k["hdt"][:, i, :], in_=ins[f"mamba370_{n}"].partition_broadcast(128)))
     lane.dma(start(out=k["h0"][:], in_=ins["rnnt_h0"]))
-    return lane.n
+def positions(k, lane):
+    return lane.dma(k.nc.gpsimd.dma_start(out=k["prow"][96:97, :], in_=k.ins["gmlpb_b_pos0"].rearrange("t o -> o t")))
 def turn(k, banks):
     view, c = flip(k, banks[0], k["rows"], ROWS, 1)
     flip_out(k, k["cols"][:].unsqueeze(1), view, c)
--- a/src/gmlpb/spatial.py
+++ b/src/gmlpb/spatial.py
@@ -26,6 +26,7 @@
         for b in range(4):
             finished(k, f"bank{b}", (pe, pe.n), copied[b])
         behind(k)
+        k.dve.hold(nc.vector, copied[-1][1])
         tap_diagonals(k)
         sums = gate_up.later(k, 2, (k.bank[5], k.bank[6]))
         gate_up.later_out(k, 2, (k.bank[5], k.bank[6]), sums)
~~~

## Why

The changed kernel fails with a RaceCondition. src/gmlpb/plan.py lays prow over the end of xt3 and the start of xt4, and vectors.load starts its DMA on qPoolDynamic before run(FRONT), where SC3 reads xt3. Moving that DMA behind the wait for SC9 removed this message and exposed a second race: tap_diagonals writes dtap at W+41728, where goff begins, without a dve wait on the goff reads in src/gmlpb/spatial.py. With that wait added the check passed; leaving it out gave a race again.

The first try moved only the prow DMA; tap_diagonals, which the change had put after the goff reads, still had no such wait.

In these runs the writes of prow and dtap failed with no wait on the reads of the overlapped tile, and own_rows, behind SC9, held before the change and in the passing version.

Read before the verdict: src/schedule.py:1-43, src/common/stream.py:1-44, src/aimv2/attention.py:1-80, src/common/lanes.py:1-42, src/common/vectors.py:1-46, src/aimv2/plan.py:1-48, src/aimv2/loads.py:1-31, src/aimv2/norm.py:1-44, src/aimv2/qkv.py:1-43, src/aimv2/dense.py:1-80, src/aimv2/gate_up.py:1-69.
